# Will this change to a Trainium2 kernel pass its check?

The kernel runs 4 model parts in a row (falcon, t5enc, olmo, t5dec) on the 8 cores of one Trainium2 chip. It is written with Tile and Bass and kept as a source tree under src/, which a build step joins into one file. The check builds it, runs it in the instruction-level simulator with the race detector on, and compares the outputs with a reference. The source before the change passes.

## The change

~~~diff
--- a/src/common/exchange.py
+++ b/src/common/exchange.py
@@ -7,6 +7,7 @@
 ROWS = dict(repeat="R p f -> S (R p) f")
 SPREAD = dict(repeat="R (i j) f -> S (R i) (j f)", sizes={"i": 16, "j": 8})
 TO_OWNERS = dict(rearrange="R (S t) c -> S (t R) c")
+TO_COLUMNS = dict(rearrange="R p S f -> S p R f")
 class Group:
     def __init__(self, slot):
         self.slot, self.due, self.sources = slot, [0] * N_CORES, [[] for _ in range(N_CORES)]
--- a/src/olmo/layer.py
+++ b/src/olmo/layer.py
@@ -15,7 +15,7 @@
 )
 from src.olmo.oproj import o_project, x_part, y_norm, y_parts
 from src.olmo.plan import (
-    GATE_UP_EARLY, IN_FLIGHT, PLAN, SLOTS, attention_tiles, down_loads, gate_up_loads, landing_tiles,
+    GATE_UP_EARLY, GATE_UP_LATE, IN_FLIGHT, PLAN, SLOTS, attention_tiles, down_loads, gate_up_loads, landing_tiles,
     make_late_matrices, make_matrices, name_slots, o_loads, qkv_loads, table_loads,
 )
 from src.olmo.qkv import (
@@ -32,11 +32,6 @@
     def early(self):
         def attention(behind):
             self.stream(qkv_loads(self), behind=behind, name="olmo_qkv")
-        def attention(behind):
-            self.stream(qkv_loads(self), behind=behind, name="olmo_qkv")
-        def hidden(_):
-            self.gate_up = gate_up_loads(self)
-            self.stream(self.gate_up[:GATE_UP_EARLY], in_flight=IN_FLIGHT, name="olmo_gate_up")
         return attention, lambda _: make_matrices(self), lambda _: self.stream(o_loads(self), name="olmo_o")
     @contextmanager
     def exchange(self, also, slots):
@@ -48,6 +43,8 @@
     def qkv(self, x):
         self.x, self.xown = x.tiles, x.own
         attention_tiles(self)
+        self.gate_up = gate_up_loads(self)
+        self.stream(self.gate_up[:GATE_UP_EARLY], in_flight=IN_FLIGHT, name="olmo_gate_up")
         self.nc.scalar.preload_act_table_set("natural_log_exp_and_others")
         transpose_x(self, 0, (4, 5, 6, 7))
         q0 = self.bank(0, [P, CW], F32, "q0")
@@ -68,11 +65,10 @@
         send_statistics(self, 6)
         project(self, v[0], "w_v", 0, range(4, KD))
         evacuate(self, "act", self.v[0][:], v[0][:])
-    def attention(self, fill):
-        fill(0, 7)
+    def attention(self, fill, finish):
+        fill(0, 7, 3)
+        finish(2)
         qk_scales(self, 6)
-        self.gate_up = gate_up_loads(self)
-        self.stream(self.gate_up[:GATE_UP_EARLY], behind=self.ex.arrived["ssq"], name="olmo_gate_up")
         for i in range(NT):
             scale_keys(self, i)
         for i in range(NT):
@@ -111,27 +107,30 @@
         make_late_matrices(self)
     def output_projection(self, fill):
         x_part(self, 0, (0, 1, 2, 3))
-        fill(1, 6)
-        fill(2, 7)
+        fill(1, 6, 7)
+        fill(2, 6, 7)
         o_project(self, 0, (4, 5))
         o_project(self, 1, (4, 5))
         x_part(self, 1, (6, 7))
-        fill(3, 5)
+        fill(3, 4, 5)
+        fill(4, 4, 5)
         x_part(self, 1, (4,), first=2)
-        fill(4, 5)
-        loads = [*self.gate_up[GATE_UP_EARLY:], *down_loads(self)]
-        self.stream(loads, behind=self.ex.arrived["y0"], in_flight=IN_FLIGHT, name="olmo_down")
+        loads = self.gate_up[GATE_UP_EARLY:GATE_UP_LATE]
+        self.stream(loads, behind=self.ex.arrived["y0"], in_flight=IN_FLIGHT, name="olmo_gate_up")
         keep_warm_in(self, self.x2ps[1, 0][:], 3)
-    def hidden(self, store_late, load_next):
+    def hidden(self, finish, store_late, load_next):
         y_norm(self, 0)
         y_parts(self, 0)
         x_part(self, 1, (5,), first=3)
-        store_late()
         early, late = range(0, 4), range(4, 8)
         gate_up_open(self, early)
         gate_up(self, early, range(0, 2), slice(0, P))
         y_norm(self, 1)
         y_parts(self, 1)
+        finish(3, 4, 5)
+        loads = [*self.gate_up[GATE_UP_LATE:], *down_loads(self)]
+        self.stream(loads, in_flight=IN_FLIGHT, name="olmo_down")
+        store_late()
         gate_up(self, early, range(0, 2), slice(P, T))
         gate_up_open(self, late)
         gate_up(self, late, range(0, 2))
--- a/src/olmo/plan.py
+++ b/src/olmo/plan.py
@@ -16,8 +16,8 @@
     "sel4": 90.78125,
     "ang": 163.0625, "gq": 203.5, "gk": 204, "ga": 95, "gm": 95.5,
     "wo0": 91, "wo1": 81.75, "late": 96,
-    **{f"w{name}{n}": at + 4 * j for n, at in enumerate((50, 124, 132, 140, 96, 104)) for j, name in enumerate("gu")},
-    "wg6": 116, "wu6": 156,
+    **{f"w{name}{n}": at + 4 * j for n, at in enumerate((50, 140, 96, 104, 112, 120)) for j, name in enumerate("gu")},
+    "wg6": 132, "wu6": 156,
 }
 SHELVES = ((0, 20), (74, 76))
 PLAN = Plan(PLACES, SHELVES)
@@ -25,7 +25,7 @@
 SLOTS = 7
 LATE_SLOTS = 2
 IN_FLIGHT = 4
-GATE_UP_EARLY = 2
+GATE_UP_EARLY, GATE_UP_LATE = 4, 10
 def name_slots(ex):
     for name in ("ssq", "mix0", "mix1", "y1"):
         ex.slot(name)
--- a/src/schedule.py
+++ b/src/schedule.py
@@ -41,11 +41,11 @@
         with stage("olmo.qkv"):
             olmo.qkv(x)
         with stage("olmo.attention"):
-            olmo.attention(t5enc.late_rows)
+            olmo.attention(t5enc.late_rows, t5enc.finish_rows)
         with stage("olmo.output_projection"):
             olmo.output_projection(t5enc.late_rows)
         with stage("olmo.hidden"):
-            olmo.hidden(store_late=t5enc.store_late_rows, load_next=t5dec.load_first)
+            olmo.hidden(t5enc.finish_rows, t5enc.store_late_rows, load_next=t5dec.load_first)
         with stage("olmo.down_product"):
             olmo.down_product(load_more=t5dec.load_more)
         with stage("olmo.final_rows"):
--- a/src/t5enc/config.py
+++ b/src/t5enc/config.py
@@ -18,7 +18,7 @@
         "g_m": (ALL8,),
         "w_gate": (None, ALL8),
         "w_up": (None, ALL8),
-        "w_down": (None, ALL8),
+        "w_down": (ALL8, None),
     }
 START = """
     T0 U0 T1 U1 T2 K0 K1 R0 E0 R1 U2 E1 T3 K2 R2 E2 U3 T4 K3 R3 U4 E3 T5 K4 R4 K5 E4 U5 R5 E5 Q0 V0
@@ -31,8 +31,8 @@
     A8 M3 A9 N4 P10 Y3 P11 X1 M4 A10 A11 F0.0 N5 O2 O3 M5
 """
 FEED_FORWARD = """
-    F0.1 X2 F0.2 F0.3 X3 O4 O5 X4 F0.4 X5 I0 Z0 G1 Z1 G2 Z2 L1 G3 Z3 D0 D1 W0 W1 L0 G4
+    F0.1 X2 F0.2 F0.3 X3 O4 O5 X4 F0.4 X5 I0 G1 G2 D0 D1 L1 G3 W0 W1 Z0 Z1 L0 G4
 """
-LATE = "Z4 G5 Z5 D2 L2"
-LATE_ROWS = ((4, 0, 256), (5, 0, 128), (3, 0, 128), (5, 128, 256), (3, 128, 256))
+LATE = "G5 D2 L2"
+LATE_ROWS = ((3, 0, 4), (4, 0, 2), (4, 2, 4), (5, 0, 2), (5, 2, 4))
 
--- a/src/t5enc/ffn.py
+++ b/src/t5enc/ffn.py
@@ -1,13 +1,14 @@
 from src.common.arena import flat
+from src.common.exchange import TO_COLUMNS
 from src.common.handover import rows_to_owners
 from src.common.hw import CW, P, tokens
 from src.common.order import let_sync_see
-from src.common.products import accumulate, evacuate, gelu, onto_every, onto_tokens, times, times_rows
+from src.common.products import evacuate, gelu, onto_every, plus, times, times_rows, transpose_blocks
 from src.common.sections import gated_section
 from src.t5enc.config import HANDED, NF, NT
 from src.t5enc.oproj import ffn_columns
-from src.t5enc.plan import N_GU, N_OUT, N_SEND, hid_view, mix_view, out_view, slots, ssq_group, xy_view
-from src.t5enc.qkv import two_halves
+from src.t5enc.plan import CHUNK, CHUNKS, N_GU, N_OUT, mix_view, out_view, part_view, slots, ssq_group, xy_view
+from src.t5enc.qkv import blocks_of, two_halves
 def hidden_products(e, i, j, bank):
     xy, halves = slots(xy_view(e, i)), two_halves(bank)
     for n, w in enumerate((e.w_g, e.w_u)):
@@ -18,7 +19,7 @@
 def gelu_tile(e, j):
     return gelu(e, e.gl[j % N_GU][:], e.gu[j % N_GU][:, 0:P])
 def multiply(e, i, j):
-    out = e.hid[i % N_SEND][:, tokens(j)]
+    out = e.hid[i][:, tokens(j)]
     return times(e, out, e.gl[j % N_GU][:], e.gu[j % N_GU][:, P : 2 * P])
 def ffn_up(e, i, j):
     bank = e.next_bank()
@@ -33,7 +34,7 @@
         s.at("products", NF): [e.w_g, e.w_u, e.xy[i]],
         s.at("scaled", NF): [*banks, rb2],
         s.at("gated", NF): [],
-        s.at("multiplied", NF): [*e.gu, *e.gl, e.hid[i % N_SEND]],
+        s.at("multiplied", NF): [*e.gu, *e.gl, e.hid[i]],
     }
     hooks = {}
     if i + 1 < NT:
@@ -44,38 +45,36 @@
         scale=lambda j: scale_hidden(e, i, j, banks[j]), gate=lambda j: gelu_tile(e, j),
         multiply=lambda j: multiply(e, i, j), buffers=N_GU, lag=1, hooks=hooks,
     )
-def group_of(i):
-    return f"ffn{i % 2}"
-def send_hid(e, i):
-    if i in (2, 3):
-        e.ex.settle(group_of(i))
-    e.spread("hid", i, hid_view(e, i), e.hid[i % N_SEND][:], settle=group_of(i))
-    e.nc.gpsimd.nop()
-    e.ex.covered(e.arrive("hid", i, [hid_view(e, i)]), ("hid", i))
-    e.hid_ex[i] = e.ex
-def down(e, i, lo, hi, bank=None):
-    bank = bank or e.next_bank()
-    for m in range(lo // P, hi // P):
-        residual = [(e.xyraw[:, m, tokens(i)], e.consts.ident[:])]
-        e.products(bank[:, tokens(m)], residual, first=m == lo // P, last=False, skip_group_check=True)
-    hidden = onto_tokens(slots(hid_view(e, i)), e.w_d[:, :, lo:hi], range(8 * NF))
-    covered = lambda product: e.hid_ex[i].covered(product, ("hid", i))
-    accumulate(e, bank[:, lo:hi], hidden, first=False, each=covered, skip_group_check=True)
-    evacuate(e, "act", e.outp[i % N_OUT][:, lo:hi], bank[:, lo:hi])
-def send_out(e, i, lo, hi):
-    src = e.outp[i % N_OUT][:, lo:hi]
+def down(e, i, chunks):
+    part = e.part[i % 2]
+    for n in chunks:
+        bank, cols = e.next_bank(), slice(n * CHUNK, (n + 1) * CHUNK)
+        e.products(bank[:], ((e.hid[i][:, tokens(j)], e.w_d[:, j, cols]) for j in range(NF)))
+        evacuate(e, ("act", "dve")[n % 2], part[:, cols], bank[:])
+    if n == CHUNKS - 1:
+        e.ex.gather(("part", i), part_view(e, i), part[:].rearrange("p (s c) -> p s c", c=CW), **TO_COLUMNS)
+        residual = blocks_of(e.next_bank(), 2)
+        transpose_blocks(e, residual, [e.xyraw[:, m, tokens(i)] for m in range(2)])
+        evacuate(e, "act", two_halves(e.outp[i % N_OUT]), residual)
+def add_parts(e, i):
+    half, landed, out = e.sums, part_view(e, i), e.outp[i % N_OUT]
+    e.ex.covered(plus(e, half[:], landed[:, 0:4, :], landed[:, 4:8, :]), ("part", i))
+    plus(e, half[:, 0:2, :], half[:, 0:2, :], half[:, 2:4, :])
+    plus(e, half[:, 0, :], half[:, 0, :], half[:, 1, :])
+    plus(e, out[:], half[:, 0, :], out[:])
+def send_out(e, i):
+    src = e.outp[i % N_OUT][:]
     if i < HANDED:
-        e.spread("out", i, out_view(e, i)[:, :, lo:hi], src, settle=group_of(i))
-        rows_to_owners(e.ex, ("own", i), e.own_rows[:, i, :], src, settle=group_of(i))
+        e.spread("out", i, out_view(e, i), src)
+        e.arrive("out", i, [out_view(e, i)])
+        rows_to_owners(e.ex, ("own", i), e.own_rows[:, i, :], src)
         return
-    e.ex.to_rank0(("rows", i), out_view(e, i), [(slice(lo, hi), src)], own=True, settle="rows", last=hi == CW)
+    e.ex.to_rank0(("rows", i), out_view(e, i), [(slice(0, CW), src)], own=True, settle="rows")
 def store_out(e, i):
-    if i < HANDED:
-        e.arrive("out", i, [out_view(e, i)], hold=True)
     e.store(e.out[i * P : (i + 1) * P, :], flat(out_view(e, i)))
     if i == NT - 1:
         return
-    seen = [out_view(e, i)] + [hid_view(e, i)] * (i < HANDED)
+    seen = [out_view(e, i), part_view(e, i)]
     if i == 0:
         seen += [mix_view(e, n) for n in range(NT)] + [t[:] for t in (*e.xy, *e.ssq)]
     let_sync_see(e, seen, one_by_one=True)
--- a/src/t5enc/layer.py
+++ b/src/t5enc/layer.py
@@ -11,11 +11,11 @@
 from src.t5enc.config import (
     ATTENTION, DH, FEED_FORWARD, HANDED, HAND_OVER, LATE, LATE_ROWS, NF, NT, START,
 )
-from src.t5enc.ffn import down, ffn_unit, ffn_up, send_hid, send_out, store_out
+from src.t5enc.ffn import add_parts, down, ffn_unit, ffn_up, send_out, store_out
 from src.t5enc.oproj import ffn_columns, ffn_row, ffn_stats, project_o, residual_t, send_xy
 from src.t5enc.plan import (
-    O_BANK, PLAN, PT_BANKS, RINGS, SCRATCH, SLOTS, S_BANKS, ZONE, attention_tiles, bias_loads, down_loads,
-    LATE_HID, exchange_tiles, first_tiles, gain_loads, hid_view, mix_view, out_view, qkv_loads, up_loads,
+    CHUNKS, O_BANK, PLAN, PT_BANKS, RINGS, SCRATCH, SLOTS, S_BANKS, ZONE, attention_tiles, bias_loads, down_loads,
+    exchange_tiles, first_tiles, gain_loads, mix_view, out_view, part_view, qkv_loads, up_loads,
 )
 from src.t5enc.qkv import project_qk, project_v, row_broadcast, row_stats, transpose_x
 class Encoder(Layer):
@@ -55,7 +55,7 @@
         self.s = [self.bank(n, (P, 1024)) for n in S_BANKS]
         run(ATTENTION, self._attention_steps())
     def feed_forward(self, *load_next):
-        self.load_next, self.hid_ex = load_next, {}
+        self.load_next = load_next
         banks = [self.bank(n) for n in range(8)]
         self.pt_bank, self.o_bank = [banks[n] for n in PT_BANKS], banks[O_BANK]
         steps = self._attention_steps() | self._feed_forward_steps()
@@ -65,17 +65,21 @@
         run(FEED_FORWARD, steps)
         return Handed([out_view(self, i) for i in range(HANDED)], own=self.own_rows)
     def late_landings(self):
-        return [*(hid_view(self, i) for i in LATE_HID), *(out_view(self, i) for i in range(HANDED, NT))]
+        late = range(HANDED, NT)
+        return [*(self.tile(f"part_in{i}", [P, 8, CW]) for i in late), *(out_view(self, i) for i in late)]
     def late(self, ex):
         self.ex = ex
         run(LATE, self._feed_forward_steps())
-    def late_rows(self, n, bank):
+    def late_rows(self, n, *banks):
         i, lo, hi = LATE_ROWS[n]
+        self.next_bank = Ring(self.bank(b) for b in banks).next
         with self.nc.named_scope("t5enc.late_rows"):
-            down(self, i, lo, hi, self.bank(bank))
-            send_out(self, i, lo, hi)
-        if n == len(LATE_ROWS) - 1:
-            let_sync_see(self, [hid_view(self, i) for i in range(HANDED, NT)], one_by_one=True)
+            down(self, i, range(lo, hi))
+    def finish_rows(self, *tiles):
+        with self.nc.named_scope("t5enc.late_rows"):
+            for i in tiles:
+                add_parts(self, i)
+                send_out(self, i)
     def store_late_rows(self):
         for i in range(HANDED, NT):
             store_out(self, i)
@@ -143,17 +147,15 @@
             ffn_unit(self, i)
             if i + 1 < NT:
                 ffn_stats(self, i + 1)
-            if i == 2:
-                self.arrive("xy", NT - 1, [self.xy[NT - 1]], hold=True)
-        def dn(i):
-            down(self, i, 0, CW)
-            send_out(self, i, 0, CW)
+        def rows(i):
+            add_parts(self, i)
+            send_out(self, i)
         def load_down(_):
             self.stream(down_loads(self), behind=self.first_hidden, name="t5enc_down")
         def load(n):
             self.load_next[n](self.ex.arrived.get(("out", 1)))
         return {
-            "F": up, "G": unit, "Z": lambda i: send_hid(self, i), "D": dn, "W": lambda i: store_out(self, i), "L": load,
-            "I": load_down,
+            "F": up, "G": unit, "D": lambda i: down(self, i, range(CHUNKS)), "W": rows, "Z": lambda i: store_out(self, i),
+            "L": load, "I": load_down,
         }
 
--- a/src/t5enc/oproj.py
+++ b/src/t5enc/oproj.py
@@ -21,8 +21,7 @@
 def send_xy(e, i):
     nc = e.nc
     e.spread("xy", i, xy_view(e, i), e.xyp[i % N_XY][:])
-    if i < NT - 1:
-        e.arrive("xy", i, [e.xy[i]])
+    e.arrive("xy", i, [e.xy[i]])
     sq, bank = e.sq[i % N_XY], e.next_bank()
     e.products(bank[:, 0:1], ((sq[:, tokens(m)], e.consts.ones[:, 0:1]) for m in range(2)))
     n = ssq_group(i)
--- a/src/t5enc/plan.py
+++ b/src/t5enc/plan.py
@@ -1,24 +1,27 @@
 from concourse import bass
 from src.common.arena import KB, Plan, flat, view
-from src.common.hw import CW, D, F32, KD, P
+from src.common.hw import CW, D, F32, KD, N_CORES, P
 from src.common.stream import Load, by_partition, by_tile, in_cuts
 from src.t5enc.config import DH, FC, HANDED, HEADS, NB, NF, NT, STRIP, T
 N_SN, N_PB, N_PT = 2, 4, 8
 N_XY = 3
 N_GU = 3
-N_SEND = 3
+CHUNK = 512
+CHUNKS = D // CHUNK
 SSQ_GROUPS = ((0,), (1,), (2, 3), (4, 5))
 N_OUT = 4
 PLACES = {
     **{f"xy{i}": 32 + 4 * i for i in range(NT)},
     "w_k": 92, "w_q": 100, "w_v": 108, "w_d": 96, "ssq_in0": 92, "ssq_in1": 92.5, "ssq_in2": 93, "ssq_in3": 94,
-    "zone": 116, "late_zone": 140.03125, "scratch": 164,
+    "zone": 116, "late_mix": 140.03125, "xyraw": 159.8125, "scratch": 164,
+    **{f"part{n}": 148.03125 + 4 * n for n in range(2)}, **{f"part_in{n}": 116 + 4 * (n - HANDED) for n in range(HANDED, NT)},
     "w_u": 0, "kt": 20, "qt": 23, "rb": 26, "xs": 29, "w_g": 56,
     **{f"bias{h}": 76 + 2.75 * h for h in range(HEADS)},
     "junk": 87, "mixq0": 87, "mixq1": 87.5, "mixt0": 88, "mixt1": 88.5,
     "xyp0": 89, "xyp1": 89.5, "xyp2": 90, "sq0": 90.5, "sq1": 91, "sq2": 91.5,
     "w_o": 188, "v": 196, "xres": 199.0625, "own_rows": 204.5,
-    **{f"hid{n}": 76 + 1.25 * n for n in range(N_SEND)}, **{f"outp{n}": 79.75 + 0.5 * n for n in range(N_OUT)},
+    **{f"hid{n}": (76 if n < 3 else 156.03125 - 3.75) + 1.25 * n for n in range(NT)},
+    **{f"outp{n}": 79.75 + 0.5 * n for n in range(N_OUT)}, "sums": 87,
     **{f"gu{n}": 81.75 + 0.5 * n for n in range(N_GU)}, **{f"gl{n}": 83.25 + 0.25 * n for n in range(N_GU)},
     **{f"rb2_{n}": 84 + 0.5 * n for n in range(2)}, **{f"sst{n}": 85 + 0.5 * n for n in range(2)},
 }
@@ -26,25 +29,24 @@
 PLAN = Plan(PLACES, SHELVES)
 RINGS = dict(start=(3, 4, 5, 6, 7, 0, 1, 2), attention=(3,), hand_over=(4, 5, 6, 7, 3), feed_forward=range(8))
 PT_BANKS, O_BANK, S_BANKS = (0, 1), 2, (4, 6)
-ZONE, LATE_ZONE, HID, XYRAW_O = 24 * KB + 32, 23 * KB, 10 * KB, 20 * KB
+ZONE = 24 * KB + 32
 SN_O = OUT_O = 0
 PB_O = SN_O + N_SN * T * 4
 PT_O = PB_O + N_PB * T * 2
 SCRATCH = PT_O + N_PT * T * 2
-LATE_HID = (NT - 2, NT - 1)
-LATE_SLOTS = len(LATE_HID) + NT - HANDED + 3
-SLOTS = 3 * NT - len(LATE_HID) + len(SSQ_GROUPS) + 2 * HANDED + 2
+LATE_SLOTS = 2 * (NT - HANDED) + 1
+SLOTS = 2 * NT + len(SSQ_GROUPS) + 3 * HANDED
 def slots(landed):
     return flat(landed).rearrange("p (k t) -> p k t", t=P)
 def mix_view(e, i):
-    zone, at = (e.late_zone, HID * i) if i < 2 else (e.zone, 4 * KB * (i - 2))
-    return view(zone, at, [8, 2 * P])
+    zone, at = (e.late_mix, i) if i < 2 else (e.zone, i - 2)
+    return view(zone, 4 * KB * at, [8, 2 * P])
 def xy_view(e, i):
     return e.xy[i][:].rearrange("p (r c) -> p r c", r=8)
-def hid_view(e, i):
-    return view(e.zone if i // 2 % 2 else e.late_zone, HID * (i % 2), [8, NF * P])
 def out_view(e, i):
     return view(e.scratch, OUT_O + 4096 * i, [8, CW])
+def part_view(e, i):
+    return out_view(e, i + HANDED) if i < HANDED else e.t[f"part_in{i}"][:]
 def ssq_group(i):
     return next(n for n, group in enumerate(SSQ_GROUPS) if i in group)
 def ssq_view(e, i):
@@ -56,8 +58,8 @@
     e.tile("g_a", [P, KD])
     e.tile("g_m", [P, 2])
 def attention_tiles(e):
-    e.make(dict(zone=[ZONE // 2], late_zone=[LATE_ZONE // 2], scratch=[SCRATCH // 2]))
-    e.xt, e.xyraw = view(e.zone, 0, [KD, T]), view(e.late_zone, XYRAW_O, [2, T])
+    e.make(dict(zone=[ZONE // 2], late_mix=[2 * 8 * 2 * P], scratch=[SCRATCH // 2], xyraw=[2, T]))
+    e.xt = view(e.zone, 0, [KD, T])
     e.bias = e.numbered("bias", HEADS, [P, STRIP])
     e.make(dict(
         junk=[D], xs=[NT, CW], qt=[2, T], kt=[2, T], v=[NT, HEADS, DH + 1], xres=[2, T], w_o=[KD, CW], w_g=[KD, FC],
@@ -74,10 +76,12 @@
     e.ssq = [e.tile(f"ssq_in{n}", [P, 8 * 32 * len(group)]) for n, group in enumerate(SSQ_GROUPS)]
     e.mixq, e.mixt = e.numbered("mixq", 2, [P, CW]), e.numbered("mixt", 2, [P, 2 * P])
     e.xyp, e.sq = e.numbered("xyp", N_XY, [P, 2 * P]), e.numbered("sq", N_XY, [P, 2 * P])
-    e.tile("w_d", [P, 8 * NF, CW])
+    e.tile("w_d", [P, NF, D])
     e.gu, e.gl = e.numbered("gu", N_GU, [P, 2 * P]), e.numbered("gl", N_GU, [P, P])
     e.rb2 = e.numbered("rb2_", 2, [P, P], F32)
-    e.hid, e.outp = e.numbered("hid", N_SEND, [P, NF * P]), e.numbered("outp", N_OUT, [P, CW])
+    e.hid, e.outp = e.numbered("hid", NT, [P, NF * P]), e.numbered("outp", N_OUT, [P, CW])
+    e.part = e.numbered("part", 2, [P, D])
+    e.tile("sums", [P, N_CORES // 2, CW], F32)
     e.sst = e.numbered("sst", 2, [P, 8 * 32])
     e.tile("own_rows", [P, HANDED, CW])
 def gain_loads(e):
@@ -96,6 +100,6 @@
             loads += in_cuts(t, by_tile(e.ins[name][:, :]), [cut])
     return loads
 def down_loads(e):
-    src, dst = e.ins["w_down"].rearrange("(r p j) n -> p r j n", p=P, j=NF), e.w_d[:].rearrange("p (r j) n -> p r j n", j=NF)
-    return [Load(e.w_d, src[:, lo : lo + 4], dst[:, lo : lo + 4]) for lo in (0, 4)]
+    src = by_partition(e.ins["w_down"][:, :])
+    return [Load(e.w_d, src[:, :, cols], e.w_d[:, :, cols]) for cols in (slice(0, D // 2), slice(D // 2, D))]
 
~~~

## Review

The diff moves the wg and wu places, raises GATE_UP_EARLY from 2 to 4, and starts that stream in qkv instead of attention. In src/olmo/plan.py, which bytes does each OLMo tile take, and which gate and up tiles make up the first four loads?

~~~text
$ cat -n src/olmo/plan.py | sed -n '1,80p'
1	from concourse import bass
2	from src.common.arena import Plan, flat, view
3	from src.common.constants import mark, zero_one
4	from src.common.hw import ALU, CW, D, F32, KD, N_CORES, P
5	from src.common.stream import Load, by_tile, on_all, weight
6	from src.olmo.config import F, FT, H, NT, T, YW
7	TABLES = ("ca_q", "sa_q", "ca_k", "sa_k")
8	PLACES = {
9	    "w_q0": 20, "w_q1": 24, "w_k0": 28, "w_k1": 188, "w_v0": 192, "w_v1": 196,
10	    "prob0": 20, "prob1": 21, "qh0": 23, "kh0": 23.5, "qh1": 24, "kh1": 24.5,
11	    "x2T": 20, **{f"hT{m}": 28 + m / 2 for m in range(FT)}, "yn0": 188, "yn1": 192,
12	    **{f"part{i}_{n}": 188 + 4 * i + n for i in range(NT) for n in range(4)},
13	    "mix_all0": 32, "mix_all1": 36, "y_all0": 40, "y_all1": 44.125, "y_own0": 48.25, "y_own1": 48.78125, "ssq_all": 49.5,
14	    "xT": 58, **{f"{name}{i}": 66 + 4 * i + n for n, name in enumerate(TABLES) for i in range(NT)},
15	    "wd0": 58, "wd1": 66, "wd2": 148, "wd3": 196,
16	    "sel4": 90.78125,
17	    "ang": 163.0625, "gq": 203.5, "gk": 204, "ga": 95, "gm": 95.5,
18	    "wo0": 91, "wo1": 81.75, "late": 96,
19	    **{f"w{name}{n}": at + 4 * j for n, at in enumerate((50, 124, 132, 140, 96, 104)) for j, name in enumerate("gu")},
20	    "wg6": 116, "wu6": 156,
21	}
22	SHELVES = ((0, 20), (74, 76))
23	PLAN = Plan(PLACES, SHELVES)
24	BEHIND = {"y0": "ssq", "part0": "mix0", "part1": "mix1", "x": "ssq"}
25	SLOTS = 7
26	LATE_SLOTS = 2
27	IN_FLIGHT = 4
28	GATE_UP_EARLY = 2
29	def name_slots(ex):
30	    for name in ("ssq", "mix0", "mix1", "y1"):
31	        ex.slot(name)
32	    for name, before in BEHIND.items():
33	        ex.share(name, before)
34	def landing_tiles(s):
35	    s.lands(s.tile("ssq_all", [4 * N_CORES, P], F32))
36	    s.mix_all = s.lands(*s.numbered("mix_all", NT, [P, N_CORES, H, P]))
37	    s.y_all = s.lands(*s.numbered("y_all", NT, [P, N_CORES, YW], F32))
38	    s.y_own = s.lands(*s.numbered("y_own", NT, [P, YW], F32))
39	    s.part_all0 = view(flat(s.y_all[0]), 0, [N_CORES, CW])
40	    s.part_all1 = [view(flat(s.y_all[1]), 1024 * n, [512]) for n in range(4)]
41	    s.x_next, s.rows1 = flat(s.mix_all[0]), flat(s.mix_all[1], keep=2)
42	def attention_tiles(s):
43	    s.make(dict(stat=[4], rsc=[4]), F32)
44	    s.make(dict(xT=[KD, T], qT=[H, T], kT=[H, T]))
45	    s.v, s.sm = s.numbered("v", NT, [P, CW]), s.numbered("sm", NT, [P, 8], F32)
46	    s.qr, s.kr = s.numbered("qr", NT, [P, CW], F32), s.numbered("kr", NT, [P, CW], F32)
47	def table_loads(s):
48	    ins, ang = s.ins, s.tile("ang", [P, 2, NT, 64])
49	    gains = [on_all(s.tile(name, [P, CW]), ins[m][:]) for name, m in (("gq", "g_qn"), ("gk", "g_kn"), ("ga", "g_a2"))]
50	    blocks = bass.AP(ins["g_m2"], 0, [[0, P // N_CORES], [CW, N_CORES], [1, CW]])
51	    angles = [Load(ang, by_tile(ins[m][:, :]), ang[:, j, :, :]) for j, m in enumerate(("cos", "sin"))]
52	    return [*gains, Load(s.tile("gm", [P, CW]), blocks), *angles]
53	def qkv_loads(s):
54	    s.w, loads = {}, []
55	    for m in ("w_q", "w_k", "w_v"):
56	        src, s.w[m] = s.ins[m].rearrange("(h p k) n -> h p k n", p=P, k=8), {}
57	        for h in range(2):
58	            t = s.tile(f"{m}{h}", [P, 8, CW])
59	            loads.append(Load(t, src[h]))
60	            s.w[m] |= {8 * h + k: t[:, k, :] for k in range(8)}
61	    return loads
62	def o_loads(s):
63	    return [weight(s, f"wo{n}", [P, KD // 2, CW], "w_o", by_tile, cut) for n, cut in enumerate((slice(0, 8), slice(8, 16)))]
64	def gate_up_loads(s):
65	    s.wgu, s.wgu_tile, loads = {}, {}, []
66	    views = [s.ins[m].rearrange("(r p i) n -> p r i n", p=P, i=2) for m in ("w_gate", "w_up")]
67	    cuts = (0, 1, 2, 3, 4, 5, 6, 8)
68	    for lo, hi in zip(cuts, cuts[1:]):
69	        for j in range(2):
70	            t = s.tile(f"w{'gu'[j]}{lo}", [P, hi - lo, 2, F])
71	            loads.append(Load(t, views[j][:, lo:hi, :, :]))
72	            for r in range(lo, hi):
73	                s.wgu[j, r], s.wgu_tile[j, r] = t[:, r - lo, :, :], t
74	    return loads
75	def down_loads(s):
76	    s.wd = s.numbered("wd", 4, [P, 2, D])
77	    src = by_tile(s.ins["w_down"][:, :])
78	    return [Load(s.wd[q], src[:, 2 * q : 2 * q + 2, :]) for q in range(4)]
79	def make_matrices(s):
80	    each = [dict(base=-4 * r, pattern=[[-1, 4]], step=1) for r in range(N_CORES)]
~~~

Lines 9-20 put sel4 at 90.78125 and late at 96; lines 67-71 show that four early loads are wg0, wu0, wg1 and wu1, so bytes 140 to 148 now fill during qkv. The diff puts sums at 87, close under sel4. Where are sel4, the late tile, HANDED and CW set, sized and used?

~~~text
$ grep -rnE 'sel4|\.sums|"late"|s\.late\b|\bHANDED\b.*= |^CW|^D, |CW =|\bCW, .* = |N_CORES = |N_CORES, .* = |NF, |KB = ' src
src/common/arena.py:2:KB = 1024
src/common/hw.py:8:N_CORES = 8
src/common/hw.py:9:CW = D // N_CORES
src/olmo/layer.py:147:        self.tile("late", [P, 4, CW], F32)
src/olmo/final.py:26:        scaled_plus(s, s.late[:, i, :], view(s.y_own[i], 0, [CW]), ss[:, i : i + 1], s.xown[:, i, :])
src/olmo/final.py:30:    times(s, s.late[:, 2 + i, :], y, s.gm[:])
src/olmo/final.py:35:    scaled_plus(s, out, s.late[:, 2 + i, :], st[:, 1:2], s.late[:, i, :])
src/olmo/plan.py:16:    "sel4": 90.78125,
src/olmo/plan.py:18:    "wo0": 91, "wo1": 81.75, "late": 96,
src/olmo/plan.py:81:    zero_one(s, s.tile("sel4", [4 * N_CORES, 4], F32), *each)
src/olmo/attention.py:10:    sums_over_ranks(s, ps[:], s.ssq_all[:], s.sel4[:])
src/falcon/config.py:12:HANDED = 3
src/falcon/attention.py:114:    send = lambda: k.ex.deliver(f"mix{s}", plan, [k.mix_in[s]], settle="late")
src/falcon/oproj.py:50:    send = lambda: k.ex.deliver(f"st{s}", plan, [k.st2[s]], settle="late")
src/t5enc/config.py:10:HANDED = 2
src/t5enc/layer.py:12:    ATTENTION, DH, FEED_FORWARD, HANDED, HAND_OVER, LATE, LATE_ROWS, NF, NT, START,
src/t5enc/plan.py:5:from src.t5enc.config import DH, FC, HANDED, HEADS, NB, NF, NT, STRIP, T
src/t5enc/plan.py:77:    e.tile("w_d", [P, 8 * NF, CW])
src/t5enc/ffn.py:7:from src.t5enc.config import HANDED, NF, NT
src/t5enc/ffn.py:14:        last = e.products(halves[:, n, :], onto_every(w, xy, NF, j))
src/t5enc/ffn.py:43:        e, s, NF, done, products=lambda j: hidden_products(e, i, j, banks[j]),
~~~

Line 81 of src/olmo/plan.py makes sel4 as four F32 columns at 90.78125, attention.py line 10 reads it, and the diff's sums is four CW-wide F32 rows from 87, so the two likely share bytes. HANDED is 2; the value of CW stays open. How does src/common/arena.py place a tile over one that still lives?

~~~text
$ cat -n src/common/arena.py | sed -n '1,80p'
1	from src.common.hw import BF, F32, P, size_of, width
2	KB = 1024
3	SBUF_BYTES = 212_832
4	CONST_BYTES = 2_112
5	TOP = SBUF_BYTES - CONST_BYTES
6	BANKS, BANK_BYTES = 8, 2048
7	LINE = 32
8	def at_kb(kb):
9	    at = int(kb * KB)
10	    assert at == kb * KB and at % LINE == 0, kb
11	    return at
12	def lines(size):
13	    return -(-size // LINE) * LINE
14	class Arena:
15	    def __init__(self, sbuf, psum):
16	        self.sbuf, self.psum, self.rooms = sbuf, psum, []
17	    def tile(self, name, shape, dtype, at, limit=TOP):
18	        size = width(shape, dtype)
19	        assert 0 <= at and at + size <= limit, f"{name}: {at} + {size} is beyond {limit}"
20	        return self.sbuf.tile(list(shape), dtype, name=name, offset=at)
21	    def bank(self, index, shape=(P, 512), dtype=F32, name="bank"):
22	        assert 0 <= index and index * BANK_BYTES + width(shape, dtype) <= BANKS * BANK_BYTES, (name, index)
23	        return self.psum.tile(list(shape), dtype, name=name, offset=index * BANK_BYTES)
24	    def close(self):
25	        for room in self.rooms:
26	            stale = room.places.keys() - room.taken
27	            assert not stale, f"places that nobody took: {sorted(stale)}"
28	class Ring:
29	    def __init__(self, members):
30	        self.members, self.turn = list(members), -1
31	    def next(self):
32	        self.turn = (self.turn + 1) % len(self.members)
33	        return self.members[self.turn]
34	class Plan:
35	    def __init__(self, places, shelves=(), rings=None):
36	        self.places, self.shelves, self.rings = places, shelves, rings or {}
37	        for lo, hi in shelves:
38	            assert at_kb(lo) < at_kb(hi) <= TOP, (lo, hi)
39	class Room:
40	    def __init__(self, arena, plan):
41	        self.arena, self.plan, self.places = arena, plan, plan.places
42	        self.shelves = [[at_kb(lo), at_kb(hi)] for lo, hi in plan.shelves]
43	        self.rings = {name: Ring(banks) for name, banks in plan.rings.items()}
44	        self.shelved, self.turns, self.taken = {}, {}, set()
45	        arena.rooms.append(self)
46	    def _shelve(self, name, size):
47	        for shelf in self.shelves:
48	            if shelf[0] + size <= shelf[1]:
49	                shelf[0] += size
50	                return shelf[0] - size
51	        raise AssertionError(f"no shelf has {size} bytes for {name}: {self.shelves}")
52	    def tile(self, name, shape, dtype=BF, *, place=None, plus=0, bufs=1):
53	        size, key = lines(width(shape, dtype)), place or name
54	        self.taken.add(key)
55	        if key in self.places:
56	            at = at_kb(self.places[key]) + plus
57	            for lo, hi in self.plan.shelves:
58	                assert at + bufs * size <= at_kb(lo) or at >= at_kb(hi), f"{name} reaches into the shelf {lo}..{hi}"
59	        else:
60	            if key not in self.shelved:
61	                self.shelved[key] = self._shelve(key, bufs * size)
62	            at = self.shelved[key]
63	        if bufs > 1:
64	            at += self.turns.setdefault(key, Ring(range(bufs))).next() * size
65	        return self.arena.tile(name, shape, dtype, at)
66	    def bank(self, key, shape=(P, 512), dtype=F32, name=None):
67	        index = self.rings[key].next() if key in self.rings else key
68	        return self.arena.bank(index, shape, dtype, name or f"bank{index}")
69	def view(tile, offset, shape, dtype=BF):
70	    unit, size = size_of(tile.dtype), width([P, *shape], dtype)
71	    assert offset % unit == 0 and size % unit == 0, (offset, size)
72	    part = tile[:, offset // unit : (offset + size) // unit]
73	    if dtype != tile.dtype:
74	        part = part.bitcast(dtype)
75	    if len(shape) == 1:
76	        return part
77	    names = "abcd"[: len(shape)]
78	    return part.rearrange(f"p ({' '.join(names)}) -> p {' '.join(names)}", **dict(zip(names[1:], shape[1:])))
79	def flat(ap, keep=1):
80	    names = "abcdef"[: len(ap.shape)]
~~~

Lines 54-65 give each tile a fixed offset. Open hazards: sums and sel4 sharing bytes near 90.78125, w_d and late at 96, part_in under wu4 and wg5, part against wd2. In src/t5enc/layer.py, where are these tiles made, and when do L1 and W run?

~~~text
$ cat -n src/t5enc/layer.py | sed -n '20,99p'
20	from src.t5enc.qkv import project_qk, project_v, row_broadcast, row_stats, transpose_x
21	class Encoder(Layer):
22	    def __init__(self, program, ins, out):
23	        super().__init__(program, ins, out, PLAN)
24	        self.ffn_steps = Steps(self.tc, "ffn", GATED)
25	    def use_banks(self, phase, tiles=None):
26	        tiles = tiles or {n: self.bank(n) for n in range(8) if n in RINGS[phase]}
27	        self.next_bank = Ring(tiles[n] for n in RINGS[phase]).next
28	    def spread(self, kind, i, dst, src, settle=None):
29	        self.ex.broadcast((kind, i), dst, src, settle=settle, **COLUMNS)
30	    def arrive(self, kind, i, tiles, hold=False):
31	        return self.ex.arrive((kind, i), tiles, hold=hold)
32	    def load_first(self):
33	        first_tiles(self)
34	        with self.nc.allow_non_contiguous_dma(reason="256 gains, 2 per partition"):
35	            self.stream(gain_loads(self), together=True, name="t5enc_gains")
36	        self.stream(qkv_loads(self), name="t5enc_qkv")
37	    def start(self, x):
38	        self.x = x.tiles
39	        attention_tiles(self)
40	        self.use_banks("start")
41	        self._constants()
42	        exponents(self, self.junk[:, 0:1], self.consts.ident[:, 0:1])
43	        self.stream([*bias_loads(self), *up_loads(self)], name="t5enc_up")
44	        run(START, self._start_steps())
45	        exchange_tiles(self)
46	        self._late_constants()
47	    def exchange(self):
48	        self.lands(*(mix_view(self, i) for i in range(2)))
49	        self.lands(self.zone[:, ZONE // 2 - 16 :], self.scratch[:, SCRATCH // 2 - 16 :])
50	        self.lands(*self.xy, *self.ssq, self.own_rows)
51	        return self.block(SLOTS)
52	    def attention(self):
53	        self.pt_bank, self.o_bank = [self.bank(n) for n in PT_BANKS], self.bank(O_BANK)
54	        self.use_banks("attention")
55	        self.s = [self.bank(n, (P, 1024)) for n in S_BANKS]
56	        run(ATTENTION, self._attention_steps())
57	    def feed_forward(self, *load_next):
58	        self.load_next, self.hid_ex = load_next, {}
59	        banks = [self.bank(n) for n in range(8)]
60	        self.pt_bank, self.o_bank = [banks[n] for n in PT_BANKS], banks[O_BANK]
61	        steps = self._attention_steps() | self._feed_forward_steps()
62	        self.use_banks("hand_over", banks)
63	        run(HAND_OVER, steps)
64	        self.use_banks("feed_forward", banks)
65	        run(FEED_FORWARD, steps)
66	        return Handed([out_view(self, i) for i in range(HANDED)], own=self.own_rows)
67	    def late_landings(self):
68	        return [*(hid_view(self, i) for i in LATE_HID), *(out_view(self, i) for i in range(HANDED, NT))]
69	    def late(self, ex):
70	        self.ex = ex
71	        run(LATE, self._feed_forward_steps())
72	    def late_rows(self, n, bank):
73	        i, lo, hi = LATE_ROWS[n]
74	        with self.nc.named_scope("t5enc.late_rows"):
75	            down(self, i, lo, hi, self.bank(bank))
76	            send_out(self, i, lo, hi)
77	        if n == len(LATE_ROWS) - 1:
78	            let_sync_see(self, [hid_view(self, i) for i in range(HANDED, NT)], one_by_one=True)
79	    def store_late_rows(self):
80	        for i in range(HANDED, NT):
81	            store_out(self, i)
82	    def _constants(self):
83	        nc = self.nc
84	        self.consts.make_late()
85	        for col in self.ssqcol:
86	            nc.vector.memset(col[:], 0.0)
87	        nc.vector.memset(self.v[:, :, :, DH : DH + 1], 1.0)
88	        nc.vector.tensor_copy(self.g_af[:], self.g_a[:])
89	    def _late_constants(self):
90	        nc = self.nc
91	        for i in range(NT):
92	            own_columns(self, "gpsimd", self.xs[:, i, :], self.x[i])
93	        for ssq in self.ssq:
94	            nc.gpsimd.memset(ssq[:], 0.0)
95	        zero_one(self, self.flip, base=1 - P, pattern=[[1, P]], step=1)
96	    def _start_steps(self):
97	        evacs = []
98	        return {
99	            "T": lambda i: transpose_x(self, i),
~~~

Line 45 places exchange_tiles in start, ahead of HAND_OVER and FEED_FORWARD, and the diff's FEED_FORWARD has L1 before W0. Those lines did not show the tiles being made. Since arena.py passes an offset to a pool, what does the library do with two overlapping tiles: wait for release, refuse, or order accesses by address?

~~~text
$ grep -rnE 'offset: int \| None|overlap|[Dd]eadlock|released|def release|stale' lib/concourse
(library or docs, not printed)
~~~

lib/concourse/tile_scheduler.py lines 119-131 show a deadlock report that can name slot waits, and tile_pool_deps_rust.pyi line 15 relates releases to allocations; the rule for overlapping offsets was not shown. In docs, when does a tile at a given offset give its bytes to a later tile, and what follows if the older tile is used after that?

~~~text
$ grep -rnE 'offset=|fixed offset|given offset|slot wait|waits? for (the )?(release|slot)|after (it|its|the) .*releas|older tile|same bytes|overlapping tile|last use' docs
(library or docs, not printed)
~~~

The docs answer in part: docs/trainium-docs/programming-models/02-tile.md lines 48-62 say overlapping offsets are allowed, waits attach to a tile's first write, and one kind of overlap stops the compile. What exactly happens when sel4 is written, then sums on its bytes, then sel4 is read again?

~~~text
$ cat -n docs/trainium-docs/programming-models/02-tile.md | sed -n '46,68p'
(library or docs, not printed)
~~~

02-tile.md line 48 shows that a tile's first write waits for the last use of tiles written earlier on its bytes. If L1 writes sel4, W0's sums waits for sel4's last reader. In src/schedule.py, named by the diff, does feed_forward take olmo.early's steps in that order, and which blocks enclose the stages?

~~~text
$ cat -n src/schedule.py | sed -n '14,58p'
14	    "olmo": (Olmo, spec_olmo),
15	    "t5dec": (Decoder, spec_t5dec),
16	}
17	def shard_spec():
18	    return {f"{name}_{k}": v for name, (_, spec) in LAYERS.items() for k, v in spec().items()}
19	def make_layers(program, ins, outs):
20	    for (name, (layer, _)), out in zip(LAYERS.items(), outs):
21	        yield layer(program, {k.removeprefix(name + "_"): v for k, v in ins.items() if k.startswith(name + "_")}, out)
22	def run(program, ins, outs):
23	    falcon, t5enc, olmo, t5dec = make_layers(program, ins, outs)
24	    stage = program.nc.named_scope
25	    with falcon.exchange_up():
26	        falcon.attention_and_up()
27	    t5enc.load_first()
28	    with falcon.exchange_down():
29	        x = falcon.down()
30	    with stage("t5enc.start"):
31	        t5enc.start(x)
32	    olmo.load_tables()
33	    with t5enc.exchange():
34	        with stage("t5enc.attention"):
35	            t5enc.attention()
36	        with stage("t5enc.feed_forward"):
37	            x = t5enc.feed_forward(*olmo.early())
38	    with olmo.exchange(t5enc.late_landings(), LATE_SLOTS):
39	        with stage("t5enc.late"):
40	            t5enc.late(olmo.ex)
41	        with stage("olmo.qkv"):
42	            olmo.qkv(x)
43	        with stage("olmo.attention"):
44	            olmo.attention(t5enc.late_rows)
45	        with stage("olmo.output_projection"):
46	            olmo.output_projection(t5enc.late_rows)
47	        with stage("olmo.hidden"):
48	            olmo.hidden(store_late=t5enc.store_late_rows, load_next=t5dec.load_first)
49	        with stage("olmo.down_product"):
50	            olmo.down_product(load_more=t5dec.load_more)
51	        with stage("olmo.final_rows"):
52	            x = olmo.final_rows(begin_next=t5dec.begin, load_more=t5dec.load_rest)
53	    with t5dec.exchange(olmo.late_landings(), LATE_SLOTS_OLMO):
54	        with stage("olmo.late_rows"):
55	            olmo.late_rows(t5dec.ex)
56	        with stage("t5dec.self_attention"):
57	            t5dec.self_attention(x)
58	        with stage("t5dec.cross_attention"):
~~~

The diff puts finish ahead of qk_scales in the OLMo attention stage, and the grep showed that attention.py line 10 reads sel4 with ssq_all. In src/olmo/attention.py, which function holds that read, and do its inputs depend on the q and k products, so that the last use of sel4 comes after the qkv loads?

~~~text
$ cat -n src/olmo/attention.py | sed -n '1,40p'
1	from src.common import softmax
2	from src.common.arena import flat
3	from src.common.exchange import COLUMNS
4	from src.common.hw import ALU, BF, CW, D, F32, P, tokens
5	from src.common.norms import inv_sqrt_on_act, sums_over_ranks
6	from src.common.products import evacuate
7	from src.olmo.config import E, EPS, H, SM_SCALE
8	def qk_scales(s, bank):
9	    ps = s.bank(bank, [P, 4], F32, "tot")
10	    sums_over_ranks(s, ps[:], s.ssq_all[:], s.sel4[:])
11	    inv_sqrt_on_act(s, s.rsc[:], ps[:], 1.0 / D, EPS)
12	def scale_queries(s, i):
13	    return evacuate(s, "act", s.tile(f"qh{i}", [P, CW])[:], s.qr[i][:], gain=s.rsc[:, 2 * i : 2 * i + 1])
14	def scale_keys(s, i):
15	    scale = s.rsc[:, 2 * i + 1 : 2 * i + 2]
16	    (s.nc.vector, s.nc.gpsimd)[i].tensor_scalar(
17	        out=s.tile(f"kh{i}", [P, CW])[:], in0=s.kr[i][:], scalar1=scale, scalar2=SM_SCALE, op0=ALU.mult, op1=ALU.mult
18	    )
19	def heads_T(s, src, dst, i, bank, engine):
20	    ps, blocks = s.bank(bank, [P, H, P], BF, "ht"), [src[:, h * E : (h + 1) * E] for h in range(H)]
21	    s.transpose(ps, dst[:, :, tokens(i)], blocks, ((engine, 0),))
22	def open_scores(s, i, banks):
23	    s.sc[i] = [s.bank(b, [P, (i + 1) * P], F32, "sc") for b in banks]
24	    for ps in s.sc[i]:
25	        softmax.open_with_mask(s, ps[:, i * P :], skip_group_check=True)
26	def scores(s, i):
27	    for h in range(H):
28	        pair = [(s.qT[:, h, tokens(i)], s.kT[:, h, 0 : (i + 1) * P])]
29	        s.products(s.sc[i][h][:], pair, first=False, skip_group_check=True)
30	def row_max(s, i, h):
31	    softmax.negated_row_max(s, s.sm[i][:, h : h + 1], s.sc[i][h][:])
32	def exponents(s, i, h):
33	    st = s.sm[i]
34	    if h == 0:
35	        s.pr[i] = s.tile(f"prob{i}", [P, H, (i + 1) * P], F32)
36	    out, sums = s.pr[i][:, h, :], st[:, 2 + h : 3 + h]
37	    softmax.exponents(s, out, s.sc[i][h][:], bias=st[:, h : h + 1], sums=sums)
38	def normalize(s, i, h):
39	    st = s.sm[i]
40	    if h == 0:
~~~

Lines 33-38 of src/schedule.py pass early's three steps to feed_forward in t5enc.exchange, while olmo.attention runs in the following olmo.exchange; attention.py lines 8-10 show that qk_scales reads sel4 there, but not where ssq_all is filled. In src/olmo/layer.py, is matrices the step L1 calls, and do send_statistics and qk_scales follow the qkv loads?

~~~text
$ cat -n src/olmo/layer.py | sed -n '28,84p'
28	        self.gu, self.fs, self.gu_fresh, self.ys = {}, {}, set(), []
29	    def load_tables(self):
30	        with self.nc.allow_non_contiguous_dma(reason="rows of 128 bytes"):
31	            self.stream(table_loads(self), together=True, name="olmo_tables")
32	    def early(self):
33	        def attention(behind):
34	            self.stream(qkv_loads(self), behind=behind, name="olmo_qkv")
35	        def attention(behind):
36	            self.stream(qkv_loads(self), behind=behind, name="olmo_qkv")
37	        def hidden(_):
38	            self.gate_up = gate_up_loads(self)
39	            self.stream(self.gate_up[:GATE_UP_EARLY], in_flight=IN_FLIGHT, name="olmo_gate_up")
40	        return attention, lambda _: make_matrices(self), lambda _: self.stream(o_loads(self), name="olmo_o")
41	    @contextmanager
42	    def exchange(self, also, slots):
43	        landing_tiles(self)
44	        self.lands(*also)
45	        with self.block(SLOTS + slots):
46	            name_slots(self.ex)
47	            yield
48	    def qkv(self, x):
49	        self.x, self.xown = x.tiles, x.own
50	        attention_tiles(self)
51	        self.nc.scalar.preload_act_table_set("natural_log_exp_and_others")
52	        transpose_x(self, 0, (4, 5, 6, 7))
53	        q0 = self.bank(0, [P, CW], F32, "q0")
54	        project(self, q0, "w_q", 0, range(0, 8))
55	        negated_sines(self)
56	        transpose_x(self, 1, (4, 5, 6, 7))
57	        v = self.vps = [self.bank(4 + i, [P, CW], F32, f"v{i}") for i in range(NT)]
58	        project(self, q0, "w_q", 0, range(8, KD))
59	        sum_squares(self, q0, 0, 0)
60	        for i in range(NT):
61	            rope_tables(self, i, "q", self.gq[:])
62	            rope_tables(self, i, "k", self.gk[:])
63	        rotate(self, q0, "q", 0, self.qr[0])
64	        project_rotate(self, 1, 0, 2)
65	        project_rotate(self, 0, 1, 1)
66	        project_rotate(self, 1, 1, 3)
67	        project(self, v[0], "w_v", 0, range(0, 4))
68	        send_statistics(self, 6)
69	        project(self, v[0], "w_v", 0, range(4, KD))
70	        evacuate(self, "act", self.v[0][:], v[0][:])
71	    def attention(self, fill):
72	        fill(0, 7)
73	        qk_scales(self, 6)
74	        self.gate_up = gate_up_loads(self)
75	        self.stream(self.gate_up[:GATE_UP_EARLY], behind=self.ex.arrived["ssq"], name="olmo_gate_up")
76	        for i in range(NT):
77	            scale_keys(self, i)
78	        for i in range(NT):
79	            scale_queries(self, i)
80	        open_scores(self, 0, (2, 3))
81	        project(self, self.vps[1], "w_v", 1, range(0, 5))
82	        heads_T(self, self.kh0, self.kT, 0, 0, "dve")
83	        heads_T(self, self.qh0, self.qT, 0, 1, "act")
84	        heads_T(self, self.kh1, self.kT, 1, 4, "dve")
~~~

The size of sums depends on D, which src/common/arena.py and the grep left open beyond CW = D // N_CORES. In src/common/hw.py, what are D and P, so that the end of sums at 87 KB can be set against sel4 at 90.78125 KB?

~~~text
$ cat -n src/common/hw.py | sed -n '1,30p'
1	from concourse import mybir
2	BF, F32 = mybir.dt.bfloat16, mybir.dt.float32
3	ALU, AX, ENG = mybir.AluOpType, mybir.AxisListType, mybir.EngineType
4	ACTF = mybir.ActivationFunctionType
5	P = 128
6	D = 2048
7	KD = D // P
8	N_CORES = 8
9	CW = D // N_CORES
10	WHOLE_CHIP = [list(range(N_CORES))]
11	MASKED = -(2.0**100)
12	ALL8 = ("core_a", "core_b", "hbm")
13	DIE = ("core_b", "hbm")
14	def tokens(i):
15	    return slice(i * P, (i + 1) * P)
16	def half_rows(e):
17	    return slice(64 * e, 64 * e + 64)
18	def size_of(dtype):
19	    return mybir.dt.size(dtype)
20	def width(shape, dtype):
21	    n = size_of(dtype)
22	    for s in shape[1:]:
23	        n *= s
24	    return n
~~~

The diff's FEED_FORWARD string runs L1 before W0 and W1, and L0 after them with the arrival of out 1 as its behind argument. In src/t5enc/layer.py, does the step L call load_next in that way?

~~~text
$ cat -n src/t5enc/layer.py | sed -n '128,160p'
128	                ffn_columns(self, 0)
129	                ffn_stats(self, 0)
130	            activate, gate = ffn_up(self, i, j)
131	            if j == 0:
132	                ffn_row(self, 0)
133	            later.pop()()
134	            activate()
135	            later.append(gate)
136	            if j == 2:
137	                ffn_columns(self, 1)
138	                ffn_stats(self, 1)
139	            if j == NF - 1:
140	                self.first_hidden = later.pop()()
141	        def unit(i):
142	            ffn_row(self, i)
143	            ffn_unit(self, i)
144	            if i + 1 < NT:
145	                ffn_stats(self, i + 1)
146	            if i == 2:
147	                self.arrive("xy", NT - 1, [self.xy[NT - 1]], hold=True)
148	        def dn(i):
149	            down(self, i, 0, CW)
150	            send_out(self, i, 0, CW)
151	        def load_down(_):
152	            self.stream(down_loads(self), behind=self.first_hidden, name="t5enc_down")
153	        def load(n):
154	            self.load_next[n](self.ex.arrived.get(("out", 1)))
155	        return {
156	            "F": up, "G": unit, "Z": lambda i: send_hid(self, i), "D": dn, "W": lambda i: store_out(self, i), "L": load,
157	            "I": load_down,
158	        }
~~~

hw.py lines 6-9 give D 2048 and CW 256; olmo/layer.py lines 32-40 make matrices step 1, and lines 68 and 73 put the statistics and qk_scales after the w_q products and the project_rotate calls, with w_v products still to follow; t5enc/layer.py lines 153-154 pass out 1 to load_next. Run order inside run was not read. Does the build find the cycle between sel4 and sums?

## Verdict

1. The change adds sums at 87 KB: 4 * 256 F32 values, 4096 bytes (hw.py 6-9), so it ends at 91 KB. sel4 lies at 90.78125 KB, with 4 F32 columns (olmo/plan.py 16, grep line 81). They share bytes.
2. Before, the diff's old places put sq0 at 90.5 there, and no sums existed.
3. L1 calls load_next[1], which is make_matrices (schedule.py 37, olmo/layer.py 40, t5enc/layer.py 153-154), so sel4 is written before W0's add_parts writes sums. The first write of sums waits for the last use of sel4 (02-tile.md 48).
4. That use is qk_scales (attention.py 8-10), called in OLMo's attention, in the next exchange block (schedule.py 33-44) and after finish(2) in the changed file. It reads ssq_all, likely filled by send_statistics (olmo/layer.py 68), after projections whose weights L0 loads behind out 1. W1 sends out 1 after it has used sums. The wait closes on itself.
5. The reverse order likely fails too: sel4 would then wait for finish(3, 4, 5) in hidden.
6. Open: late at 96 against w_d; wg1 and wu1 at 140-148 against late_mix; part_in2 at 116 against wu4; part, hid and xyraw against wd2 and wu6; out_view reuse across cores; slot counts; PSUM banks. None was closed, and the cycle weighs most. The build likely stops with a deadlock.

Forecast: deadlock.

## The check

~~~text
tile_stack_falcon_t5_olmo_t5dec_b.py: 49 modules, 3274 lines
E   concourse.bass_interp.DeadlockException: Deadlock detected!
E   Tile sums_13654 (needed by I-15594, InstTensorTensor from src/common/products.py:57) is waiting for a slot of tag 'offset=89088 bytes=4096 bufs=1 align_bytes=32' of pool 'arena' (bufs=1); live tiles on the bytes of that tag's free slots: sel4_15358.
E   If tiles on the same bytes must be live at the same time, give one of them other bytes, for example with offset= or a larger ring window.
Core 0 deadlocked waiting for tile slot sums_13654 (space=SB, bytes=524288, tag=Some("offset=89088 bytes=4096 bufs=1 align_bytes=32_arena_95")) in I-15594
(cores stuck: [0]; every core's waits and its program are in check.log)
1 failed
~~~

## Finding the cause

The build stopped as forecast: sums at offset 89088, 4096 bytes long, waits on sel4 for instruction I-15594. Bytes that neither tile's neighbours use are wanted. In the changed src/t5enc/plan.py, which places and shelves lie between 84 and 92 KB, and which tiles are made beside sums?

~~~text
$ cat -n src/t5enc/plan.py | sed -n '5,84p'
5	from src.t5enc.config import DH, FC, HANDED, HEADS, NB, NF, NT, STRIP, T
6	N_SN, N_PB, N_PT = 2, 4, 8
7	N_XY = 3
8	N_GU = 3
9	CHUNK = 512
10	CHUNKS = D // CHUNK
11	SSQ_GROUPS = ((0,), (1,), (2, 3), (4, 5))
12	N_OUT = 4
13	PLACES = {
14	    **{f"xy{i}": 32 + 4 * i for i in range(NT)},
15	    "w_k": 92, "w_q": 100, "w_v": 108, "w_d": 96, "ssq_in0": 92, "ssq_in1": 92.5, "ssq_in2": 93, "ssq_in3": 94,
16	    "zone": 116, "late_mix": 140.03125, "xyraw": 159.8125, "scratch": 164,
17	    **{f"part{n}": 148.03125 + 4 * n for n in range(2)}, **{f"part_in{n}": 116 + 4 * (n - HANDED) for n in range(HANDED, NT)},
18	    "w_u": 0, "kt": 20, "qt": 23, "rb": 26, "xs": 29, "w_g": 56,
19	    **{f"bias{h}": 76 + 2.75 * h for h in range(HEADS)},
20	    "junk": 87, "mixq0": 87, "mixq1": 87.5, "mixt0": 88, "mixt1": 88.5,
21	    "xyp0": 89, "xyp1": 89.5, "xyp2": 90, "sq0": 90.5, "sq1": 91, "sq2": 91.5,
22	    "w_o": 188, "v": 196, "xres": 199.0625, "own_rows": 204.5,
23	    **{f"hid{n}": (76 if n < 3 else 156.03125 - 3.75) + 1.25 * n for n in range(NT)},
24	    **{f"outp{n}": 79.75 + 0.5 * n for n in range(N_OUT)}, "sums": 87,
25	    **{f"gu{n}": 81.75 + 0.5 * n for n in range(N_GU)}, **{f"gl{n}": 83.25 + 0.25 * n for n in range(N_GU)},
26	    **{f"rb2_{n}": 84 + 0.5 * n for n in range(2)}, **{f"sst{n}": 85 + 0.5 * n for n in range(2)},
27	}
28	SHELVES = ((202.0625, 203.5),)
29	PLAN = Plan(PLACES, SHELVES)
30	RINGS = dict(start=(3, 4, 5, 6, 7, 0, 1, 2), attention=(3,), hand_over=(4, 5, 6, 7, 3), feed_forward=range(8))
31	PT_BANKS, O_BANK, S_BANKS = (0, 1), 2, (4, 6)
32	ZONE = 24 * KB + 32
33	SN_O = OUT_O = 0
34	PB_O = SN_O + N_SN * T * 4
35	PT_O = PB_O + N_PB * T * 2
36	SCRATCH = PT_O + N_PT * T * 2
37	LATE_SLOTS = 2 * (NT - HANDED) + 1
38	SLOTS = 2 * NT + len(SSQ_GROUPS) + 3 * HANDED
39	def slots(landed):
40	    return flat(landed).rearrange("p (k t) -> p k t", t=P)
41	def mix_view(e, i):
42	    zone, at = (e.late_mix, i) if i < 2 else (e.zone, i - 2)
43	    return view(zone, 4 * KB * at, [8, 2 * P])
44	def xy_view(e, i):
45	    return e.xy[i][:].rearrange("p (r c) -> p r c", r=8)
46	def out_view(e, i):
47	    return view(e.scratch, OUT_O + 4096 * i, [8, CW])
48	def part_view(e, i):
49	    return out_view(e, i + HANDED) if i < HANDED else e.t[f"part_in{i}"][:]
50	def ssq_group(i):
51	    return next(n for n, group in enumerate(SSQ_GROUPS) if i in group)
52	def ssq_view(e, i):
53	    n = ssq_group(i)
54	    view = e.ssq[n][:].rearrange("p (r k c) -> p r k c", r=8, c=32)
55	    return view[:, :, SSQ_GROUPS[n].index(i), :]
56	def first_tiles(e):
57	    e.w_qkv = e.tiles(("w_q", "w_k", "w_v"), [P, KD, CW])
58	    e.tile("g_a", [P, KD])
59	    e.tile("g_m", [P, 2])
60	def attention_tiles(e):
61	    e.make(dict(zone=[ZONE // 2], late_mix=[2 * 8 * 2 * P], scratch=[SCRATCH // 2], xyraw=[2, T]))
62	    e.xt = view(e.zone, 0, [KD, T])
63	    e.bias = e.numbered("bias", HEADS, [P, STRIP])
64	    e.make(dict(
65	        junk=[D], xs=[NT, CW], qt=[2, T], kt=[2, T], v=[NT, HEADS, DH + 1], xres=[2, T], w_o=[KD, CW], w_g=[KD, FC],
66	        w_u=[KD, FC], flip=[P], split=[2 * NT], split2=[2 * NT],
67	    ))
68	    e.make(dict(
69	        rb=[T], g_af=[KD], ssx=[NT], rstd=[NT], ssq2=[8 * NT], rstd2=[NT], nmax=[2 * 2 * NT],
70	        rinv=[NT * HEADS],
71	    ), F32)
72	    e.ssqcol = e.numbered("ssqcol", 2, [P, 32])
73	    e.ssqrow = [e.tile(f"ssqrow{n}", [P, 32 * len(group)]) for n, group in enumerate(SSQ_GROUPS)]
74	def exchange_tiles(e):
75	    e.xy = e.numbered("xy", NT, [P, 16 * P])
76	    e.ssq = [e.tile(f"ssq_in{n}", [P, 8 * 32 * len(group)]) for n, group in enumerate(SSQ_GROUPS)]
77	    e.mixq, e.mixt = e.numbered("mixq", 2, [P, CW]), e.numbered("mixt", 2, [P, 2 * P])
78	    e.xyp, e.sq = e.numbered("xyp", N_XY, [P, 2 * P]), e.numbered("sq", N_XY, [P, 2 * P])
79	    e.tile("w_d", [P, NF, D])
80	    e.gu, e.gl = e.numbered("gu", N_GU, [P, 2 * P]), e.numbered("gl", N_GU, [P, P])
81	    e.rb2 = e.numbered("rb2_", 2, [P, P], F32)
82	    e.hid, e.outp = e.numbered("hid", NT, [P, NF * P]), e.numbered("outp", N_OUT, [P, CW])
83	    e.part = e.numbered("part", 2, [P, D])
84	    e.tile("sums", [P, N_CORES // 2, CW], F32)
~~~

The message names I-15594, an InstTensorTensor from src/common/products.py line 57, as the instruction held back. In check.log, which other instructions are listed around sums and sel4, so that the chain of waits is seen?

~~~text
$ grep -rnE 'sums_|sel4|waiting for|live tiles' check.log
6:Core 0, ins I-15595, InstTensorTensor from src/common/products.py:57 deadlocked waiting for instruction I-15594, InstTensorTensor from src/common/products.py:57 to complete in instruction I-15595
7:Core 0, ins I-15596, InstTensorTensor from src/common/products.py:57 deadlocked waiting for instruction I-15594, InstTensorTensor from src/common/products.py:57 to complete in instruction I-15596
8:Core 0, ins I-15596, InstTensorTensor from src/common/products.py:57 deadlocked waiting for instruction I-15595, InstTensorTensor from src/common/products.py:57 to complete in instruction I-15596
9:Core 0, ins I-15597, InstTensorTensor from src/common/products.py:57 deadlocked waiting for instruction I-15596, InstTensorTensor from src/common/products.py:57 to complete in instruction I-15597
10:Core 0, ins I-15597, InstTensorTensor from src/common/products.py:57 deadlocked waiting for instruction I-15595, InstTensorTensor from src/common/products.py:57 to complete in instruction I-15597
11:Core 0, ins I-15597, InstTensorTensor from src/common/products.py:57 deadlocked waiting for instruction I-15594, InstTensorTensor from src/common/products.py:57 to complete in instruction I-15597
12:Core 0, ins I-15598, InstRemoteDMABroadcastHostgenTriggerAnt from src/common/exchange.py:41 deadlocked waiting for instruction I-15597, InstTensorTensor from src/common/products.py:57 to complete in instruction I-15598
13:Core 0, ins I-15599, InstRemoteWaitInc from src/common/exchange.py:99 deadlocked waiting for instruction I-15598, InstRemoteDMABroadcastHostgenTriggerAnt from src/common/exchange.py:41 to complete in instruction I-15599
14:Core 0, ins I-15600, InstRemoteDMABroadcastHostgenTriggerAnt from src/common/exchange.py:41 deadlocked waiting for instruction I-15597, InstTensorTensor from src/common/products.py:57 to complete in instruction I-15600
15:Core 0, ins I-15600, InstRemoteDMABroadcastHostgenTriggerAnt from src/common/exchange.py:41 deadlocked waiting for instruction I-15599, InstRemoteWaitInc from src/common/exchange.py:99 to start in instruction I-15600
16:Core 0, ins I-15601, InstRemoteWaitInc from src/common/exchange.py:99 deadlocked waiting for instruction I-15600, InstRemoteDMABroadcastHostgenTriggerAnt from src/common/exchange.py:41 to complete in instruction I-15601
17:Core 0, ins I-15602, InstTensorTensor from src/common/products.py:57 deadlocked waiting for instruction I-15596, InstTensorTensor from src/common/products.py:57 to complete in instruction I-15602
18:Core 0, ins I-15602, InstTensorTensor from src/common/products.py:57 deadlocked waiting for instruction I-15597, InstTensorTensor from src/common/products.py:57 to complete in instruction I-15602
19:Core 0, ins I-15602, InstTensorTensor from src/common/products.py:57 deadlocked waiting for instruction I-15594, InstTensorTensor from src/common/products.py:57 to complete in instruction I-15602
[cut]
~~~

The first printed lines of the failure do not show which call makes the first add_parts. In the changed src/t5enc/layer.py, do the steps D, L, W and Z call down, load_next, add_parts with send_out, and store_out, so that the order of sel4 and sums is settled?

~~~text
$ cat -n src/t5enc/layer.py | sed -n '140,165p'
140	            if j == 2:
141	                ffn_columns(self, 1)
142	                ffn_stats(self, 1)
143	            if j == NF - 1:
144	                self.first_hidden = later.pop()()
145	        def unit(i):
146	            ffn_row(self, i)
147	            ffn_unit(self, i)
148	            if i + 1 < NT:
149	                ffn_stats(self, i + 1)
150	        def rows(i):
151	            add_parts(self, i)
152	            send_out(self, i)
153	        def load_down(_):
154	            self.stream(down_loads(self), behind=self.first_hidden, name="t5enc_down")
155	        def load(n):
156	            self.load_next[n](self.ex.arrived.get(("out", 1)))
157	        return {
158	            "F": up, "G": unit, "D": lambda i: down(self, i, range(CHUNKS)), "W": rows, "Z": lambda i: store_out(self, i),
159	            "L": load, "I": load_down,
160	        }
~~~

check.log lines 6-19 chain from I-15594 through the later parts of add_parts to the broadcasts; t5enc/plan.py line 26 ends sst1 at 86, so bytes 86 to 87 carry nothing after bias3 there. Do places of the other layers, such as t5dec, put a tile on bytes 86 to 90 while sums still lives?

~~~text
$ grep -rnE '[^0-9.](7[0-9]|8[0-9]|90)(\.[0-9]+)?( \+|[,})])|SHELVES = ' src
src/t5dec/plan.py:9:    "wcv": 20, "wo": 87, "wcq": 58, "wco": 66, "wd4": 87, "wd5": 89.5, "cs_pT2": 60, "cs_pT3": 62,
src/t5dec/plan.py:14:    "g_a_row": 84, "g_c_row": 84, "g_m_row": 84.5,
src/t5dec/plan.py:15:    "mix1_all": 0, "u1_all": 4, "mix2_all": 8, "u2_all": 12, "outg": 16, "hid_all": 74,
src/t5dec/plan.py:18:SHELVES = ((48, 58), (166, 172), (96, 104))
src/olmo/plan.py:16:    "sel4": 90.78125,
src/olmo/plan.py:18:    "wo0": 91, "wo1": 81.75, "late": 96,
src/olmo/plan.py:22:SHELVES = ((0, 20), (74, 76))
src/falcon/plan.py:10:    x2=80,
src/falcon/plan.py:11:    mix_src=88,
src/falcon/plan.py:15:SHELVES = ((189, 201),)
src/t5enc/plan.py:19:    **{f"bias{h}": 76 + 2.75 * h for h in range(HEADS)},
src/t5enc/plan.py:20:    "junk": 87, "mixq0": 87, "mixq1": 87.5, "mixt0": 88, "mixt1": 88.5,
src/t5enc/plan.py:21:    "xyp0": 89, "xyp1": 89.5, "xyp2": 90, "sq0": 90.5, "sq1": 91, "sq2": 91.5,
src/t5enc/plan.py:24:    **{f"outp{n}": 79.75 + 0.5 * n for n in range(N_OUT)}, "sums": 87,
src/t5enc/plan.py:25:    **{f"gu{n}": 81.75 + 0.5 * n for n in range(N_GU)}, **{f"gl{n}": 83.25 + 0.25 * n for n in range(N_GU)},
src/t5enc/plan.py:26:    **{f"rb2_{n}": 84 + 0.5 * n for n in range(2)}, **{f"sst{n}": 85 + 0.5 * n for n in range(2)},
src/t5enc/plan.py:28:SHELVES = ((202.0625, 203.5),)
~~~

With sums moved down, the OLMo hidden stage still runs finish(3, 4, 5), so sums lives that long. In the changed src/olmo/layer.py, do load_next and the later loads come after that finish call, so that no tile of the next layer is written over sums first?

~~~text
$ cat -n src/olmo/layer.py | sed -n '100,158p'
100	        evacuate(self, "act", self.v[1][:], self.vps[1][:])
101	        self.tile("x2T", [P, KD, T])
102	        self.keep_warm(1, 0)
103	        normalize(self, 1, 0)
104	        normalize(self, 1, 1)
105	        probs_T(self, 1, (4, 5))
106	        mix_heads(self, 1, (6, 7))
107	        make_late_matrices(self)
108	    def output_projection(self, fill):
109	        x_part(self, 0, (0, 1, 2, 3))
110	        fill(1, 6, 7)
111	        fill(2, 6, 7)
112	        o_project(self, 0, (4, 5))
113	        o_project(self, 1, (4, 5))
114	        x_part(self, 1, (6, 7))
115	        fill(3, 4, 5)
116	        fill(4, 4, 5)
117	        x_part(self, 1, (4,), first=2)
118	        loads = self.gate_up[GATE_UP_EARLY:GATE_UP_LATE]
119	        self.stream(loads, behind=self.ex.arrived["y0"], in_flight=IN_FLIGHT, name="olmo_gate_up")
120	        keep_warm_in(self, self.x2ps[1, 0][:], 3)
121	    def hidden(self, finish, store_late, load_next):
122	        y_norm(self, 0)
123	        y_parts(self, 0)
124	        x_part(self, 1, (5,), first=3)
125	        early, late = range(0, 4), range(4, 8)
126	        gate_up_open(self, early)
127	        gate_up(self, early, range(0, 2), slice(0, P))
128	        y_norm(self, 1)
129	        y_parts(self, 1)
130	        finish(3, 4, 5)
131	        loads = [*self.gate_up[GATE_UP_LATE:], *down_loads(self)]
132	        self.stream(loads, in_flight=IN_FLIGHT, name="olmo_down")
133	        store_late()
134	        gate_up(self, early, range(0, 2), slice(P, T))
135	        gate_up_open(self, late)
136	        gate_up(self, late, range(0, 2))
137	        gate_up(self, range(0, 8), range(2, 14))
138	        load_next()
139	        self.nc.scalar.preload_act_table_set("silu_and_others")
140	        finish_hidden(self, range(14, KD))
141	        for i in range(NT):
142	            self.ex.broadcast("yown", self.y_own[i][:], self.ys[i][:], settle="part", **TO_OWNERS)
143	        self.ex.arrive("yown", self.y_own, hold=True)
144	    def down_product(self, load_more):
145	        self.nc.scalar.preload_act_table_set("natural_log_exp_and_others")
146	        self.tile("late", [P, 4, CW], F32)
147	        self.part = [self.tiles([f"part{i}_{n}" for n in range(4)], [P, 512]) for i in range(NT)]
148	        down_late_last(self, 0, (0, 1, 2), (0, 1, 2))
149	        for n in range(4):
150	            if n == 3:
151	                down(self, 0, n, (n,))
152	            send_partials(self, 0, n, "part0")
153	        load_more(self.ex.last_send)
154	        self.ex.arrive("part0", [self.part_all0])
155	        down(self, 1, 0, (5,))
156	        send_partials(self, 1, 0, "part1")
157	        own_rows(self, 4)
158	        down(self, 1, 1, (6,))
~~~

No place printed for olmo starts a tile between 86 and 87, and olmo/layer.py lines 130 and 138 put load_next after finish(3, 4, 5); tile sizes of t5dec were not read. Does the kernel build and pass when sums starts at 86 KB and ends below sel4?

The message names sums at offset 89088, 4096 bytes long, waiting for its slot in I-15594 while sel4 lives on the same bytes. sums spans 87 to 91 KB; sel4 starts at 90.78125 KB. The step L1 (layer.py 155-156, FEED_FORWARD) writes sel4 before W0 calls add_parts (layer.py 150-152), the first write of sums. That write waits for the last use of sel4, qk_scales (attention.py 8-10), which runs in the next exchange block, after finish(2). check.log lines 6-19 show the later sums and the broadcasts held behind I-15594. The line of the change that set it off is "sums": 87 in src/t5enc/plan.py.

~~~diff
--- a/src/t5enc/plan.py
+++ b/src/t5enc/plan.py
@@ -21,7 +21,7 @@
     "xyp0": 89, "xyp1": 89.5, "xyp2": 90, "sq0": 90.5, "sq1": 91, "sq2": 91.5,
     "w_o": 188, "v": 196, "xres": 199.0625, "own_rows": 204.5,
     **{f"hid{n}": (76 if n < 3 else 156.03125 - 3.75) + 1.25 * n for n in range(NT)},
-    **{f"outp{n}": 79.75 + 0.5 * n for n in range(N_OUT)}, "sums": 87,
+    **{f"outp{n}": 79.75 + 0.5 * n for n in range(N_OUT)}, "sums": 86,
     **{f"gu{n}": 81.75 + 0.5 * n for n in range(N_GU)}, **{f"gl{n}": 83.25 + 0.25 * n for n in range(N_GU)},
     **{f"rb2_{n}": 84 + 0.5 * n for n in range(2)}, **{f"sst{n}": 85 + 0.5 * n for n in range(2)},
 }
~~~

With sums on 86 to 90 KB, sel4 no longer shares its bytes, and sst1 ends at 86. The build likely gets past I-15594, and the check likely passes. The risks not closed by reading are slot counts, reuse of out_view across cores, and the PSUM banks of the late rows.

~~~text
tile_stack_falcon_t5_olmo_t5dec_b.py: 49 modules, 3274 lines
E   concourse.bass_interp.DeadlockException: Deadlock detected!
E   Tile wu4_16201 (needed by I-23364, InstRemoteWaitInc from src/common/stream.py:42) is waiting for a slot of tag 'offset=118784 bytes=4096 bufs=1 align_bytes=32' of pool 'arena' (bufs=1); all of that tag's slots are held by part_in2_15926.
E   If the tiles on a line above must be live at the same time, raise bufs= for their tag or give some of them another tag.
E   If tiles on the same bytes must be live at the same time, give one of them other bytes, for example with offset= or a larger ring window.
Core 0 deadlocked waiting for tile slot wu4_16201 (space=SB, bytes=524288, tag=Some("offset=118784 bytes=4096 bufs=1 align_bytes=32_arena_95")) in I-23364
(cores stuck: [0]; every core's waits and its program are in check.log)
1 failed
~~~

The build got past sums and now stops at wu4, offset 118784 or 116 KB, which part_in2 holds. In the diff, store_out puts part_view into let_sync_see, and store_late comes after the stream that loads wu4. In src/common/order.py, what does let_sync_see do with a tile, and on which engine?

~~~text
$ cat -n src/common/order.py | sed -n '1,40p'
1	from concourse import mybir
2	SYNC = mybir.DependencyInfo(mybir.DependencyClass.Sync, mybir.DependencyReason.DATA)
3	def run(script, steps):
4	    for step in script.split():
5	        steps[step[0]](*map(int, step[1:].split(".")))
6	def hold_back(tc, inst, behind, reason):
7	    tc.add_manual_dep(inst, behind.ins.name, SYNC, reason=reason)
8	def let_sync_see(layer, aps, one_by_one=False):
9	    sync = layer.nc.sync
10	    lowered = [sync.lower_ap(ap) for ap in aps]
11	    for some in [[ap] for ap in lowered] if one_by_one else [lowered]:
12	        sync.keepalive_nop(some)
13	class Unread:
14	    def __init__(self, tc, tiles):
15	        self.tc, self.tiles = tc, [(tile, None) for tile in tiles]
16	    def write(self, emit):
17	        tile, writer = self.tiles.pop(0)
18	        one = emit(tile)
19	        if writer is not None:
20	            self.tc.declare_no_dep(one.ins, writer, reason="it is never read")
21	        self.tiles.append((tile, one.ins.name))
22	        return one
~~~

The stuck instruction comes from src/common/stream.py line 42. In src/common/stream.py, on which queue do the loads go, and what do behind and in_flight make line 42 wait for?

~~~text
$ cat -n src/common/stream.py | sed -n '1,75p'
1	from src.common.hw import P
2	from src.common.order import hold_back
3	SEMS = 16
4	BUSY, FREE = 2048, 8192
5	class Load:
6	    def __init__(self, tile, src, out=None, queue="sync"):
7	        self.tile, self.src, self.out, self.queue = tile, src, tile[:] if out is None else out, queue
8	def by_partition(src):
9	    return src.rearrange("(p k) n -> p k n", p=P)
10	def by_tile(src):
11	    return src.rearrange("(k p) n -> p k n", p=P)
12	def weight(layer, name, shape, src, rows=by_partition, cut=None):
13	    whole = rows(layer.ins[src][:, :])
14	    return Load(layer.tile(name, shape), whole if cut is None else whole[:, cut, :])
15	def in_cuts(tile, src, cuts):
16	    return [Load(tile, src[:, lo:hi], tile[:, lo:hi]) for lo, hi in cuts]
17	def as_row(tile, src):
18	    return Load(tile, src.rearrange("(o c) -> o c", o=1))
19	def on_all(tile, src):
20	    return Load(tile, src.unsqueeze(0).broadcast_to((P, src.shape[0])))
21	class Section:
22	    def __init__(self, ins):
23	        self.ins = ins
24	class Stream:
25	    def __init__(self, tc):
26	        self.tc, self.nc, self.turn = tc, tc.nc, 0
27	        self.sems, self.seen = [tc.alloc_semaphore(f"stream{n}") for n in range(SEMS)], {}
28	    def _turns(self, loads, together):
29	        turns, count = [], {}
30	        for n in range(len(loads)):
31	            sem = self.sems[(self.turn + (0 if together else n)) % SEMS]
32	            count[sem.name] = count.get(sem.name, 0) + 16
33	            turns.append((sem, count[sem.name]))
34	        self.turn += 1 if together else len(loads)
35	        return [turns[-1]] * len(loads) if together else turns
36	    def __call__(self, loads, *, behind=None, in_flight=SEMS, desc=None, together=False, name="loads"):
37	        turns, done = self._turns(loads, together), {}
38	        for load, turn in zip(loads, turns):
39	            tile = load.tile.tensor.name
40	            assert self.seen.setdefault(tile, loads) is loads, f"{tile} is in two lists: its parts would load in turn"
41	            done.setdefault(turn, []).append(load.tile)
42	        with self.tc.tile_critical(done=done, name=name):
43	            section = self.tc.active_crit_inst
44	            for n, (load, (sem, _)) in enumerate(zip(loads, turns)):
45	                queue = getattr(self.nc, load.queue)
46	                if n >= in_flight and not together:
47	                    queue.wait_ge(*turns[n - in_flight])
48	                how = {} if desc is None else {"max_dma_last_dim": desc}
49	                queue.dma_start(out=load.out, in_=load.src, **how).then_inc(sem, 16)
50	        if behind is not None:
51	            hold_back(self.tc, section, behind, "leave the DMA engines to the exchange")
52	        return Section(section)
53	    def plain(self, queue, dst, src):
54	        return getattr(self.nc, queue).dma_start(dst, src)
~~~

Which instructions does check.log hold back behind I-23364, and does a NoOp from src/common/order.py that reads part_in2 stand among them? The diff's store_out is the one printed place so far that names part_view after add_parts.

~~~text
$ grep -rnE 'part_in[0-9]_|for instruction I-23364,' check.log
6:Core 0, ins I-23365, InstNoOp from src/common/stream.py:42 deadlocked waiting for instruction I-23364, InstRemoteWaitInc from src/common/stream.py:42 to start in instruction I-23365
7:Core 0, ins I-17080, BassTileCriticalSection from src/common/stream.py:42 deadlocked waiting for instruction I-23364, InstRemoteWaitInc from src/common/stream.py:42 to start in instruction I-17080
18:Core 0, ins I-17094, InstRemoteWaitInc from src/common/stream.py:42 deadlocked waiting for instruction I-23364, InstRemoteWaitInc from src/common/stream.py:42 to complete in instruction I-17094
961:Core 0, ins I-23421, InstRemoteWaitInc from src/common/stream.py:42 deadlocked waiting for instruction I-23364, InstRemoteWaitInc from src/common/stream.py:42 to start in instruction I-23421
12529:Core 0, ins I-22668, BassTilePoolBoundary (release boundary of pool arena) from src/common/program.py:19 deadlocked waiting for instruction I-23364, InstRemoteWaitInc from src/common/stream.py:42 to complete in instruction I-22668
46484:E   Tile wu4_16201 (needed by I-23364, InstRemoteWaitInc from src/common/stream.py:42) is waiting for a slot of tag 'offset=118784 bytes=4096 bufs=1 align_bytes=32' of pool 'arena' (bufs=1); all of that tag's slots are held by part_in2_15926.
~~~

stream.py lines 42-49 put the gate and up loads in order on sync, order.py line 12 makes let_sync_see a sync NoOp that names the tile, and the grep of check.log shows stream instructions and one pool boundary held by I-23364; no NoOp on part_in2 was shown. In src/common/exchange.py, how does gather tie the arrival to the landed tile?

~~~text
$ cat -n src/common/exchange.py | sed -n '44,123p'
44	        self._owe(name, [(rank, count) for rank in range(N_CORES)])
45	        for rank in range(N_CORES) if group else ():
46	            group.due[rank] += self.nc.gpsimd.remote_dma_broadcast_local_sem_inc
47	            group.sources[rank].append(src)
48	        for key in (self._key(None), self._key(name)):
49	            self.tc.add_to_no_dep_group(key, self.cc.last_trigger.ins)
50	    def gather(self, name, dst, src, *, settle=None, **pattern):
51	        self.broadcast(name, dst, src, settle=settle, **pattern)
52	        self.arrive(name, [dst])
53	    def _post(self, arm, name, moves, group):
54	        to = [[(*arm.to(rank, engines), dst) for rank, dst in dsts] for engines, _, dsts in moves]
55	        local = group and group.slot
56	        if len(moves) == 1 and len(to[0]) == 1:
57	            (engines, src, _), [[(pnc, rid, dst)]] = moves[0], to
58	            return self.cc.remote_dma(
59	                dst, src, remote_sem=self.slot(name), local_sem=local, pid=pnc, routing_id=rid,
60	                dma_engine_mask=mask_of(engines),
61	            )
62	        return self.cc.remote_dma_fused(
63	            [
64	                bass.RemoteDMATransfer(
65	                    dma_engine_mask=mask_of(engines), srcs=[src],
66	                    dsts=[bass.Dst(dst, rid=rid, pnc=pnc, write_sem=self.slot(name).sem) for pnc, rid, dst in dsts],
67	                )
68	                for (engines, src, _), dsts in zip(moves, to)
69	            ],
70	            local_sem=local,
71	        )
72	    def send(self, name, plan, *, settle=None, apart=False):
73	        group = self._group(settle) if settle else None
74	        plans = [plan(rank) for rank in range(N_CORES)]
75	        for rank, moves in enumerate(plans):
76	            used = [e for lane, _, _ in moves for e in lane]
77	            assert len(used) == len({*used}), (rank, used)
78	            for lane, src, dsts in moves:
79	                self._owe(name, [(to, len(lane)) for to, _ in dsts])
80	                if group:
81	                    group.due[rank] += len(lane)
82	                    group.sources[rank].append(src)
83	        for arm in arms(self.tc):
84	            if plans[arm.rank]:
85	                sent = self._post(arm, name, plans[arm.rank], group)
86	                if apart:
87	                    self.tc.declare_no_dep(sent.ins, group=self._key(None), reason="it shares no bytes with them")
88	    def deliver(self, name, plan, tiles, **how):
89	        self.send(name, plan, **how)
90	        self.arrive(name, tiles)
91	    @property
92	    def last_send(self):
93	        return self.cc.last_trigger
94	    def arrive(self, name, tiles, *, rank=None, hold=False):
95	        due = self._due[name]
96	        if rank is None:
97	            assert len({*due}) == 1 and due[0], (name, due)
98	        count = due[rank or 0]
99	        marker = self.cc.wait_inc(self.slot(name), count, acquire=[t[:] for t in tiles], block_collective=hold)
100	        if rank is None:
101	            del self._due[name]
102	        self.arrived[name] = marker
103	        return marker
104	    def settle(self, name):
105	        group = self._groups[name]
106	        due, sources = group.due, group.sources
107	        group.due, group.sources = [0] * N_CORES, [[] for _ in range(N_CORES)]
108	        if len({*due}) == 1:
109	            every = []
110	            for ap in (ap for one in sources for ap in one):
111	                if not any(ap is one for one in every):
112	                    every.append(ap)
113	            if due[0]:
114	                self.cc.wait_inc(group.slot, due[0], acquire_for_writing=every, block_collective=True)
115	            return
116	        for arm in arms(self.tc):
117	            if due[arm.rank]:
118	                self.cc.wait_inc(
119	                    group.slot, due[arm.rank], acquire_for_writing=sources[arm.rank], block_collective=True
120	                )
121	    def to_rank0(
122	        self, name, tile, pieces, cuts=((0, N_CORES),), *, store=None, own=False, lanes=None, settle=None,
123	        engines=(ENG.Pool,), last=True,
~~~

exchange.py lines 94-103 make the arrival a wait_inc marker that acquires the landed tile; covered lies outside those lines and remains unread. A patch would name part_in on sync inside finish_rows. Does src/t5enc/layer.py still import let_sync_see, and where do its calls, finish_rows and the seen list stand?

~~~text
$ grep -rnE 'let_sync_see|seen (\+)?= |def finish_rows|send_out\(self|add_parts\(self' src
src/common/stream.py:27:        self.sems, self.seen = [tc.alloc_semaphore(f"stream{n}") for n in range(SEMS)], {}
src/common/order.py:8:def let_sync_see(layer, aps, one_by_one=False):
src/t5dec/ffn.py:5:from src.common.order import let_sync_see
src/t5dec/ffn.py:61:    let_sync_see(st, [t[:] for t in (*weights, *st.arriving, st.wcv, st.wco)])
src/t5enc/layer.py:6:from src.common.order import let_sync_see, run
src/t5enc/layer.py:78:    def finish_rows(self, *tiles):
src/t5enc/layer.py:81:                add_parts(self, i)
src/t5enc/layer.py:82:                send_out(self, i)
src/t5enc/layer.py:151:            add_parts(self, i)
src/t5enc/layer.py:152:            send_out(self, i)
src/t5enc/ffn.py:5:from src.common.order import let_sync_see
src/t5enc/ffn.py:77:    seen = [out_view(e, i), part_view(e, i)]
src/t5enc/ffn.py:79:        seen += [mix_view(e, n) for n in range(NT)] + [t[:] for t in (*e.xy, *e.ssq)]
src/t5enc/ffn.py:80:    let_sync_see(e, seen, one_by_one=True)
~~~

src/t5enc/layer.py line 6 still imports let_sync_see; ffn.py line 77 names part_view for each i below NT - 1, and finish_rows at lines 78-82 makes no such call. Does the kernel build and pass when sync sees each late part in finish_rows, ahead of the loads, and store_out names just the parts of handed rows?

The message names wu4 at offset 118784, 116 KB, whose slot part_in2 holds (t5enc/plan.py 17). In ffn.py line 77 the change made store_out name part_view for each i below NT - 1, so store_late calls let_sync_see on part_in2, a sync NoOp (order.py 8-12). store_late stands at olmo/layer.py 133, after the stream of lines 118-119 that loads wu4 and the one of lines 131-132, and stream.py 42-49 puts the loads on sync too. The load waits for the last use of part_in2, and that use stands behind it. wg5 at 120 and wu5 at 124 share bytes with part_in3 and part_in4 and likely stop the same way. Before the change late_rows made its let_sync_see call before the loads, and store_out named hid_view only for i below HANDED.

~~~diff
--- a/src/t5enc/ffn.py
+++ b/src/t5enc/ffn.py
@@ -74,7 +74,7 @@
     e.store(e.out[i * P : (i + 1) * P, :], flat(out_view(e, i)))
     if i == NT - 1:
         return
-    seen = [out_view(e, i), part_view(e, i)]
+    seen = [out_view(e, i)] + [part_view(e, i)] * (i < HANDED)
     if i == 0:
         seen += [mix_view(e, n) for n in range(NT)] + [t[:] for t in (*e.xy, *e.ssq)]
     let_sync_see(e, seen, one_by_one=True)
--- a/src/t5enc/layer.py
+++ b/src/t5enc/layer.py
@@ -80,6 +80,7 @@
             for i in tiles:
                 add_parts(self, i)
                 send_out(self, i)
+            let_sync_see(self, [part_view(self, i) for i in tiles], one_by_one=True)
     def store_late_rows(self):
         for i in range(HANDED, NT):
             store_out(self, i)
~~~

The last sync use of part_in2 now comes in attention, and that of part_in3 and part_in4 ahead of the last loads in hidden, so wu4, wg5 and wu5 likely get their slots. The build likely finishes and the check likely passes; slot counts and reuse of out_view across cores remain unread.

~~~text
tile_stack_falcon_t5_olmo_t5dec_b.py: 49 modules, 3275 lines
E   concourse.bass_interp.DeadlockException: Deadlock detected!
E   Tile mem0_18456 (needed by I-23383, InstRemoteWaitInc from src/common/stream.py:42) is waiting for a slot of tag 'offset=139264 bytes=4096 bufs=1 align_bytes=32' of pool 'arena' (bufs=1); live tiles on the bytes of that tag's free slots: wg6_16204.
E   If tiles on the same bytes must be live at the same time, give one of them other bytes, for example with offset= or a larger ring window.
Core 0 deadlocked waiting for tile slot mem0_18456 (space=SB, bytes=524288, tag=Some("offset=139264 bytes=4096 bufs=1 align_bytes=32_arena_95")) in I-23383
(cores stuck: [0]; every core's waits and its program are in check.log)
1 failed
~~~

part_in is past; the build now stops at mem0, offset 139264 or 136 KB, held by wg6, which the change moved from 116 to 132. The grep printed src/t5dec/plan.py lines 9-18 in part. Where does that file put mem0 and the other tiles between 96 and 164 KB, and which are loaded first?

~~~text
$ cat -n src/t5dec/plan.py | sed -n '1,80p'
1	from src.common.arena import Plan
2	from src.common.hw import CW, D, F32, KD, N_CORES, P
3	from src.common.stream import Load, as_row, weight
4	from src.t5dec.config import FL, HALF, KF, OWN_TILES, RT, S, T
5	PLACES = {
6	    "wq": 104, "wk": 112, "wv": 120, "wck": 128,
7	    "wg0": 104, "wu0": 109, "wg1": 114, "wu1": 119, **{f"cs_p{n}": 124 + 2 * n for n in range(4)},
8	    "cs_pT0": 132, "cs_pT1": 134,
9	    "wcv": 20, "wo": 87, "wcq": 58, "wco": 66, "wd4": 87, "wd5": 89.5, "cs_pT2": 60, "cs_pT3": 62,
10	    **{f"memT{n}": 172 + 4 * n for n in range(RT)}, "wd6": 172, "wd7": 174.5,
11	    **{f"{name}{n}": 177.5 + 0.5 * (3 * n + i) for n in range(5) for i, name in enumerate(("gs", "gl", "us"))},
12	    **{f"mem{n}": 136 + 4 * n for n in range(OWN_TILES)}, "wg2": 136, "wu2": 141, "wg3": 146, "wu3": 151,
13	    **{f"wd{n}": 156 + 2.5 * n for n in range(4)},
14	    "g_a_row": 84, "g_c_row": 84, "g_m_row": 84.5,
15	    "mix1_all": 0, "u1_all": 4, "mix2_all": 8, "u2_all": 12, "outg": 16, "hid_all": 74,
16	    "kT": 28, "hT": 40, "v": 44,
17	}
18	SHELVES = ((48, 58), (166, 172), (96, 104))
19	PLAN = Plan(PLACES, SHELVES, dict(units=(1, 0)))
20	SLOTS = 3 + 4 + 1 + 5 + 4 + 1 + 2
21	def landing_tiles(st):
22	    slots = [KD, T]
23	    st.make(dict(mix1_all=slots, u1_all=slots, u2_all=slots, mix2_all=[2, KD, HALF], hid_all=[KF, T]))
24	    st.tiles(("rows1", "rows2"), [N_CORES, T], F32)
25	    st.arriving = st.lands(st.mix1_all, st.u1_all, st.u2_all, st.mix2_all, st.hid_all, st.rows1, st.rows2)
26	    st.lands(*st.memT[OWN_TILES:], st.tile("outg", [P, N_CORES, CW]))
27	def attention_tiles(st):
28	    st.memT = st.numbered("memT", RT, [P, KD, P])
29	    st.make(dict(xs=[CW], kT=[2, S], v=[RT, CW]))
30	def row(st, name, n):
31	    return [as_row(st.tile(f"{name}_row", [1, n]), st.ins[name][:])]
32	def square(st, name):
33	    return [weight(st, name, [P, KD, CW], name[0] + "_" + name[1:])]
34	def memory(st, n):
35	    return [Load(st.tile(f"mem{n}", [P, D]), st.ins["mem"][P * n : P * n + P, :])]
36	def gate_up(st, n):
37	    cut = slice(4 * n, 4 * n + 4)
38	    parts = (("wg", "w_gate"), ("wu", "w_up"))
39	    return [weight(st, f"{t}{n}", [P, 4, FL], src, cut=cut) for t, src in parts]
40	def down(st, parts):
41	    return [weight(st, f"wd{n}", [P, 5, CW], "w_down", cut=slice(5 * n, 5 * n + 5)) for n in parts]
42	def first_loads(st):
43	    return row(st, "g_a", D) + memory(st, 0) + square(st, "wck") + memory(st, 1)
44	def projection_loads(st):
45	    return square(st, "wq") + square(st, "wk")
46	def more_loads(st):
47	    loads = square(st, "wv") + memory(st, 2) + row(st, "g_c", CW) + row(st, "g_m", CW) + square(st, "wcv")
48	    return loads + memory(st, 3) + square(st, "wo")
49	def cross_loads(st):
50	    return square(st, "wcq") + gate_up(st, 0)
51	def hidden_loads(st, down_ahead):
52	    return gate_up(st, 1) + square(st, "wco") + gate_up(st, 2) + gate_up(st, 3) + down(st, down_ahead)
~~~

olmo/layer.py lines 137-140 use gate_up over range(2, 14), then load_next, then finish_hidden over range(14, KD). Where do load_first, finish_hidden, gate_up and the use of wgu stand in src?

~~~text
$ grep -rnE 'def load_first|def load_more|first_loads|memory_loads|mem_loads|\.wgu|def finish_hidden|def gate_up|wgu_tile|"mem' src
src/t5dec/config.py:27:        "mem": ("hbm", None),
src/t5dec/layer.py:13:    PLAN, SLOTS, attention_tiles, cross_loads, down, first_loads, hidden_loads, landing_tiles, more_loads,
src/t5dec/layer.py:22:    def load_first(self):
src/t5dec/layer.py:23:        self.stream(first_loads(self), desc=BUSY, name="t5dec_first")
src/t5dec/layer.py:24:    def load_more(self, behind):
src/t5dec/plan.py:10:    **{f"memT{n}": 172 + 4 * n for n in range(RT)}, "wd6": 172, "wd7": 174.5,
src/t5dec/plan.py:12:    **{f"mem{n}": 136 + 4 * n for n in range(OWN_TILES)}, "wg2": 136, "wu2": 141, "wg3": 146, "wu3": 151,
src/t5dec/plan.py:28:    st.memT = st.numbered("memT", RT, [P, KD, P])
src/t5dec/plan.py:35:    return [Load(st.tile(f"mem{n}", [P, D]), st.ins["mem"][P * n : P * n + P, :])]
src/t5dec/plan.py:36:def gate_up(st, n):
src/t5dec/plan.py:42:def first_loads(st):
src/t5dec/memory.py:8:    memT, slots = st.memT[n], st.t[f"mem{n}"][:].rearrange("r (d k) -> r k d", k=KD)
src/t5dec/memory.py:16:        st.ex.send(f"mem{n}", lambda rank: [(ALL_ENGINES, src, [(rank ^ 1, dst)])], settle="shared", apart=True)
src/t5dec/memory.py:18:        st.ex.arrive(f"mem{n}", [st.memT[OWN_TILES + n]])
src/olmo/plan.py:64:def gate_up_loads(s):
src/olmo/plan.py:65:    s.wgu, s.wgu_tile, loads = {}, {}, []
src/olmo/plan.py:73:                s.wgu[j, r], s.wgu_tile[j, r] = t[:, r - lo, :, :], t
src/olmo/ffn.py:5:def gate_up_open(s, ms):
src/olmo/ffn.py:9:def gate_up_pair(s, m, j, k, cols=slice(0, T)):
src/olmo/ffn.py:10:    return s.wgu[j, k // 2][:, k % 2, tokens(m)], s.x2T[:, k, cols]
src/olmo/ffn.py:11:def gate_up(s, ms, ks, cols=slice(0, T)):
src/olmo/ffn.py:18:def finish_hidden(s, ks):
src/olmo/ffn.py:21:    weights = list({id(s.wgu_tile[j, k // 2]): s.wgu_tile[j, k // 2] for k in ks for j in range(2)}.values())
src/t5enc/layer.py:32:    def load_first(self):
~~~

t5dec/plan.py lines 42-43 load g_a_row at 84, mem0 at 136, wck at 128 and mem1 at 140 first, so wg6 at 132 to 140 lies under wck and mem0. In src/olmo/ffn.py, what do finish_hidden and its weights list at line 21 do, and which tiles do indices 14 and 15 use?

~~~text
$ cat -n src/olmo/ffn.py | sed -n '1,50p'
1	from src.common.hw import ACTF, F32, KD, P, tokens
2	from src.common.products import evacuate, times
3	from src.common.sections import GATED, Steps, gated_section
4	from src.olmo.config import FT, T
5	def gate_up_open(s, ms):
6	    for m in ms:
7	        s.gu[m] = s.bank(m, [P, 2, T], F32, f"gu{m}")
8	        s.gu_fresh.add(m)
9	def gate_up_pair(s, m, j, k, cols=slice(0, T)):
10	    return s.wgu[j, k // 2][:, k % 2, tokens(m)], s.x2T[:, k, cols]
11	def gate_up(s, ms, ks, cols=slice(0, T)):
12	    for k in ks:
13	        for m in ms:
14	            for j in range(2):
15	                pair = [gate_up_pair(s, m, j, k, cols)]
16	                s.products(s.gu[m][:, j, cols], pair, first=m in s.gu_fresh, last=k == KD - 1, skip_group_check=True)
17	                s.gu_fresh.discard(m)
18	def finish_hidden(s, ks):
19	    nc, steps = s.nc, Steps(s.tc, "gate_up", [step for step in GATED if step != "scaled"])
20	    s.hT, sg = s.numbered("hT", FT, [P, T]), s.numbered("sg", 2, [P, T], F32)
21	    weights = list({id(s.wgu_tile[j, k // 2]): s.wgu_tile[j, k // 2] for k in ks for j in range(2)}.values())
22	    done = {steps.at("products", FT): [*weights, s.x2T], steps.at("gated", FT): []}
23	    done |= {steps.at("multiplied", m + 1): [s.hT[m], s.gu[m]] for m in range(FT)}
24	    done[steps.at("multiplied", FT)] += sg
25	    def products(m):
26	        for k in ks:
27	            for j in range(2):
28	                pair = [gate_up_pair(s, m, j, k)]
29	                last = s.products(s.gu[m][:, j, :], pair, first=False, last=k == KD - 1, skip_group_check=True)
30	        return last
31	    gated_section(
32	        s, steps, FT, done, products=products,
33	        gate=lambda m: nc.scalar.activation(sg[m % 2][:], s.gu[m][:, 0, :], ACTF.Silu),
34	        multiply=lambda m: times(s, s.hT[m][:], s.gu[m][:, 1, :], sg[m % 2][:]),
35	        buffers=2,
36	        last=lambda: steps.wait(nc.gpsimd, "products", 1),
37	    )
38	def down(s, i, n, banks, part=None):
39	    w = 512 // len(banks)
40	    for c in range(len(banks)) if part is None else (part,):
41	        ps = s.bank(banks[c], [P, w], F32, "dn")
42	        down_sum(s, ps, i, n * 512 + c * w, range(FT))
43	        down_copy(s, ps, i, n, c)
44	def down_sum(s, ps, i, lo, ks):
45	    w = lambda k: s.wd[k // 2][:, k % 2, lo : lo + ps.shape[1]]
46	    pairs = ((s.hT[k][:, tokens(i)], w(k)) for k in ks)
47	    s.products(ps[:], pairs, first=ks[0] == 0, last=ks[-1] == FT - 1)
48	def down_copy(s, ps, i, n, c=0):
49	    w = ps.shape[1]
50	    evacuate(s, "dve" if (n + c) % 2 else "act", s.part[i][n][:, c * w : (c + 1) * w], ps[:])
~~~

The order of loads inside first_loads is settled; the wait of wg6's last use on the stuck stream is not. In check.log, at the head of the list, which instructions are held back by I-23383 and its section?

~~~text
$ cat -n check.log | sed -n '1,30p'
1	INFO:   [tile-dce] test_tile_stack_falcon_t5_olmo_t5dec_b: removed unused tile 'm8a' (IR name 'm8a_197', tag 'offset=198304 bytes=32 bufs=1 align_bytes=32_arena_95', space SB): no instruction reads or writes it
2	INFO:   [tile-dce] test_tile_stack_falcon_t5_olmo_t5dec_b: removed unused tile 'm8a' (IR name 'm8a_200', tag 'offset=198336 bytes=32 bufs=1 align_bytes=32_arena_95', space SB): no instruction reads or writes it
3	INFO:   [tile-dce] test_tile_stack_falcon_t5_olmo_t5dec_b: removed unused tile 'm8a' (IR name 'm8a_203', tag 'offset=198304 bytes=32 bufs=1 align_bytes=32_arena_95', space SB): no instruction reads or writes it
4	INFO:   [tile-dce] test_tile_stack_falcon_t5_olmo_t5dec_b: removed unused tile 'm8a' (IR name 'm8a_206', tag 'offset=198336 bytes=32 bufs=1 align_bytes=32_arena_95', space SB): no instruction reads or writes it
5	INFO:   [tile-sched] seeded slot tags at schedule_block entry: 444
6	Core 0, ins I-23384, InstRemoteWaitInc from src/common/stream.py:42 deadlocked waiting for instruction I-23383, InstRemoteWaitInc from src/common/stream.py:42 to start in instruction I-23384
7	Core 0, ins I-23385, InstRemoteWaitInc from src/common/stream.py:42 deadlocked waiting for instruction I-23384, InstRemoteWaitInc from src/common/stream.py:42 to start in instruction I-23385
8	Core 0, ins I-23386, InstNoOp from src/common/stream.py:42 deadlocked waiting for instruction I-23385, InstRemoteWaitInc from src/common/stream.py:42 to start in instruction I-23386
9	Core 0, ins I-23386, InstNoOp from src/common/stream.py:42 deadlocked waiting for instruction I-23383, InstRemoteWaitInc from src/common/stream.py:42 to start in instruction I-23386
10	Core 0, ins I-23386, InstNoOp from src/common/stream.py:42 deadlocked waiting for instruction I-23384, InstRemoteWaitInc from src/common/stream.py:42 to start in instruction I-23386
11	Core 0, ins I-18460, BassTileCriticalSection from src/common/stream.py:42 deadlocked waiting for instruction I-23386, InstNoOp from src/common/stream.py:42 to start in instruction I-18460
12	Core 0, ins I-18460, BassTileCriticalSection from src/common/stream.py:42 deadlocked waiting for instruction I-23383, InstRemoteWaitInc from src/common/stream.py:42 to start in instruction I-18460
13	Core 0, ins I-18460, BassTileCriticalSection from src/common/stream.py:42 deadlocked waiting for instruction I-23385, InstRemoteWaitInc from src/common/stream.py:42 to start in instruction I-18460
14	Core 0, ins I-18460, BassTileCriticalSection from src/common/stream.py:42 deadlocked waiting for instruction I-23384, InstRemoteWaitInc from src/common/stream.py:42 to start in instruction I-18460
15	Core 0, ins I-18465, InstRemoteWaitInc from src/common/stream.py:42 deadlocked waiting for instruction I-18460, BassTileCriticalSection from src/common/stream.py:42 to start in instruction I-18465
[cut]
~~~

ffn.py lines 18-22 show finish_hidden reading wg6 and wu6 for indices 14 and 15 in a section of its own, and check.log lines 6-11 show the section of the stuck stream held by I-23383. Does the kernel build and pass when wg6 swaps bytes with wg5 and wu5?

The message names mem0 at offset 139264, 136 KB, waiting for bytes that wg6 holds. The change moved wg6 from 116 to 132 in olmo/plan.py, so its 8 KB end at 140 and reach under t5dec's wck at 128 and mem0 at 136 (t5dec/plan.py 6, 12). load_next (olmo/layer.py 138) streams first_loads, g_a_row, mem0, wck and mem1, and finish_hidden, the last reader of wg6 (ffn.py 18-30), follows at line 140. check.log lines 6-11 show the stream's section held by I-23383; finish_hidden likely cannot start ahead of it. Lines 127-137 read the first six pairs of gate and up tiles before load_next, so wg5 and wu5 may lie under those loads. The line that set it off is "wg6": 132.

~~~diff
--- a/src/olmo/plan.py
+++ b/src/olmo/plan.py
@@ -16,8 +16,8 @@
     "sel4": 90.78125,
     "ang": 163.0625, "gq": 203.5, "gk": 204, "ga": 95, "gm": 95.5,
     "wo0": 91, "wo1": 81.75, "late": 96,
-    **{f"w{name}{n}": at + 4 * j for n, at in enumerate((50, 140, 96, 104, 112, 120)) for j, name in enumerate("gu")},
-    "wg6": 132, "wu6": 156,
+    **{f"w{name}{n}": at + 4 * j for n, at in enumerate((50, 140, 96, 104, 112, 132)) for j, name in enumerate("gu")},
+    "wg6": 120, "wu6": 156,
 }
 SHELVES = ((0, 20), (74, 76))
 PLAN = Plan(PLACES, SHELVES)
~~~

wg6 on 120 to 128 shares no byte with g_a_row, mem0, wck or mem1, while wg5 and wu5 on 132 to 140 have had their last use before load_next. The build likely finishes and the check likely passes; slot counts and out_view reuse across cores stay unread.

~~~text
tile_stack_falcon_t5_olmo_t5dec_b.py: 49 modules, 3275 lines
Relative error of output 0 in the simulator: 4.741e-03
Relative error of output 1 in the simulator: 6.383e-03
Relative error of output 2 in the simulator: 7.227e-03
Relative error of output 3 in the simulator: 8.186e-03
1 passed
~~~

The fix was run again with one part left out at a time (lines of the changed kernel):
- src/olmo/plan.py:19: needed; without it: E   concourse.bass_interp.DeadlockException: Deadlock detected!
- src/t5enc/ffn.py:77: needed; without it: E   concourse.bass_interp.DeadlockException: Deadlock detected!
- src/t5enc/layer.py:83: not needed, the check passes without it.
- src/t5enc/plan.py:24: needed; without it: E   concourse.bass_interp.DeadlockException: Deadlock detected!

What is left of the fix, which passes:

~~~diff
--- a/src/olmo/plan.py
+++ b/src/olmo/plan.py
@@ -16,8 +16,8 @@
     "sel4": 90.78125,
     "ang": 163.0625, "gq": 203.5, "gk": 204, "ga": 95, "gm": 95.5,
     "wo0": 91, "wo1": 81.75, "late": 96,
-    **{f"w{name}{n}": at + 4 * j for n, at in enumerate((50, 140, 96, 104, 112, 120)) for j, name in enumerate("gu")},
-    "wg6": 132, "wu6": 156,
+    **{f"w{name}{n}": at + 4 * j for n, at in enumerate((50, 140, 96, 104, 112, 132)) for j, name in enumerate("gu")},
+    "wg6": 120, "wu6": 156,
 }
 SHELVES = ((0, 20), (74, 76))
 PLAN = Plan(PLACES, SHELVES)
--- a/src/t5enc/ffn.py
+++ b/src/t5enc/ffn.py
@@ -74,7 +74,7 @@
     e.store(e.out[i * P : (i + 1) * P, :], flat(out_view(e, i)))
     if i == NT - 1:
         return
-    seen = [out_view(e, i), part_view(e, i)]
+    seen = [out_view(e, i)] + [part_view(e, i)] * (i < HANDED)
     if i == 0:
         seen += [mix_view(e, n) for n in range(NT)] + [t[:] for t in (*e.xy, *e.ssq)]
     let_sync_see(e, seen, one_by_one=True)
--- a/src/t5enc/plan.py
+++ b/src/t5enc/plan.py
@@ -21,7 +21,7 @@
     "xyp0": 89, "xyp1": 89.5, "xyp2": 90, "sq0": 90.5, "sq1": 91, "sq2": 91.5,
     "w_o": 188, "v": 196, "xres": 199.0625, "own_rows": 204.5,
     **{f"hid{n}": (76 if n < 3 else 156.03125 - 3.75) + 1.25 * n for n in range(NT)},
-    **{f"outp{n}": 79.75 + 0.5 * n for n in range(N_OUT)}, "sums": 87,
+    **{f"outp{n}": 79.75 + 0.5 * n for n in range(N_OUT)}, "sums": 86,
     **{f"gu{n}": 81.75 + 0.5 * n for n in range(N_GU)}, **{f"gl{n}": 83.25 + 0.25 * n for n in range(N_GU)},
     **{f"rb2_{n}": 84 + 0.5 * n for n in range(2)}, **{f"sst{n}": 85 + 0.5 * n for n in range(2)},
 }
~~~

## Why

Three pairs of tiles sharing bytes stopped the build. W0 first writes sums over sel4, which L1 wrote and qk_scales reads in the next block. The load of wu4 stands ahead of store_late, which named part_in2. The load of mem0 stands ahead of finish_hidden, which reads wg6. With any one cure left out the build deadlocked; with all three the check passed. The runs do not isolate how the waits of sums and mem0 closed.

The first try's list of open risks left out part_in2 against wu4, open in point 6; that pair stopped the next build.

In these runs the build stopped where a tile's first write stood in source order ahead of a use of the tile written earlier on its bytes; none of these pairs stood so before the change or when it passed.

Read before the verdict: src/olmo/plan.py:1-80, src/common/arena.py:1-80, src/t5enc/layer.py:20-99, docs/trainium-docs/programming-models/02-tile.md:46-68, src/schedule.py:14-58, src/olmo/attention.py:1-40, src/olmo/layer.py:28-84, src/common/hw.py:1-30, src/t5enc/layer.py:128-160.
